# Will this change to a Trainium2 kernel pass its check?

The kernel runs 3 model parts in a row (unet, mamba780, pythia1b) on the 8 cores of one Trainium2 chip. It is written with Tile and Bass and kept as a source tree under src/, which a build step joins into one file. The check builds it, runs it in the instruction-level simulator with the race detector on, and compares the outputs with a reference. The source before the change passes.

## The change

~~~diff
--- a/src/common/consts.py
+++ b/src/common/consts.py
@@ -44,5 +44,7 @@
     v.tensor_reduce(m["sel4"], m["identf"].rearrange("p (g k) -> p k g", g=4), AX.X, ALU.add).then_inc(s.dve)
     v.wait_ge(s.dve, n.dve + 10)
     v.tensor_copy(m["sel4b"], m["sel4"]).then_inc(s.dve)
-    return n._replace(dve=n.dve + 11, pool=n.pool + 11)
+    v.wait_ge(s.pool, n.pool + 10)
+    v.tensor_copy(m["trib"], m["tri"]).then_inc(s.dve)
+    return n._replace(dve=n.dve + 12, pool=n.pool + 11)
 
--- a/src/common/kit.py
+++ b/src/common/kit.py
@@ -17,9 +17,9 @@
         self.pe, self.act, self.dve, self.pool = (tc.alloc_semaphore(f"{n}_at") for n in ("pe", "act", "dve", "pool"))
         self.par = [tc.alloc_semaphore(f"par{i}") for i in range(5)]
         self.ring = [tc.alloc_semaphore(f"ring{i}") for i in range(RING)]
-        self.sent, self.gone = (tc.alloc_semaphore(n) for n in ("sent", "gone"))
+        self.sent, self.gone, self.settled = (tc.alloc_semaphore(n) for n in ("sent", "gone", "settled"))
         self.recv = [tc.alloc_semaphore(f"recv{i}", fresh=True) for i in range(LANES)]
-        self.credit = [tc.alloc_semaphore(f"credit{i}", fresh=True) for i in range(3)]
+        self.credit = [tc.alloc_semaphore(f"credit{i}", fresh=True) for i in range(4)]
 def whole(tensor):
     return tensor[tuple(slice(None) for _ in tensor.shape)]
 class Kit:
--- a/src/mamba/block.py
+++ b/src/mamba/block.py
@@ -1,22 +1,23 @@
 from src.common import exchange
 from src.mamba import handover, out, prenorm, proj, ssd
-def run(kit, n):
-    m, s, g = kit.m, kit.s, kit.nc.gpsimd
+def project(kit, n):
     xg_at = n.dve + 2
     n = prenorm.run(kit, n)
-    n = proj.run(kit, n, xg_at)
+    return proj.run(kit, n, xg_at)
+def scan(kit, n):
+    m, s, g = kit.m, kit.s, kit.nc.gpsimd
     n = ssd.states(kit, n)
     n = ssd.chunk(kit, n, 0, n.pool)
     n = ssd.values(kit, n, 0)
+    first = n.pool
     n = handover.block(kit, n, 2, (1, 2))
-    n = ssd.chunk(kit, n, 1, n.pool - 2)
+    n = ssd.chunk(kit, n, 1, first)
+    n = out.run(kit, n, 2, 7)
     n = ssd.values(kit, n, 1)
-    for b, banks in ((0, (6, 7)), (1, (3, 4)), (3, (6, 7))):
-        n = handover.block(kit, n, b, banks)
-    g.wait_ge(s.pe, n.pe)
-    exchange.grant(kit, 2, [m["Z2"], m["Z0"], m["Z1"]])
-    n = out.run(kit, n, 2, 0)
-    n = ssd.chunk(kit, n, 2, n.pool - 3)
-    n = out.run(kit, n, 0, 1)
-    return out.run(kit, n, 1, 2)
+    for b in (0, 1, 3):
+        n = handover.block(kit, n, b, (1, 2))
+    g.wait_ge(s.act, n.act)
+    exchange.grant(kit, 3, [m["Z0"], m["Z1"]])
+    exchange.grant(kit, 0, [m["GP"]])
+    return n
 
--- a/src/mamba/config.py
+++ b/src/mamba/config.py
@@ -11,5 +11,5 @@
 }
 GA, GO, TV, TP = 0, 12, 15, 27
 ORDER = (2, 0, 1)
-PG, Z, DT, U, WO, END = 33, 39, 45, 51, 57, 58
+PG, Z, DT, U, WO, END = 34, 40, 46, 52, 58, 59
 
--- a/src/mamba/handover.py
+++ b/src/mamba/handover.py
@@ -2,6 +2,7 @@
 from src.mamba.config import COLS
 def block(kit, n, b, banks):
     nc, m, s = kit.nc, kit.m, kit.s
+    a, g = nc.scalar, nc.gpsimd
     y = m["y0n"][:, b, 0:1280].rearrange("p (r x) -> p r x", x=160)
     nc.tensor.wait_ge(s.act, n.act)
     nc.tensor.wait_ge(s.dve, n.dve)
@@ -13,21 +14,20 @@
             mm = nc.tensor.transpose(out, m["G0"][:, 5 * half + k, 128 * b : 128 * b + 128], m["identb"])
         mm.then_inc(s.pe)
     first, second = (kit.psb(i)[:, 0:640].rearrange("p (t k) -> p t k", k=128) for i in banks)
-    nc.scalar.wait_ge(s.pe, n.pe + 1)
-    nc.scalar.copy(y[:, 0:5, 0:128], first).then_inc(s.act)
-    nc.vector.wait_ge(s.pe, n.pe + 2)
-    nc.vector.tensor_copy(y[:, 5:8, 0:128], second[:, 0:3]).then_inc(s.dve)
-    for a in range(2):
-        nc.vector.tensor_copy(y[:, :, 128 + 16 * a : 144 + 16 * a], second[:, 3 + a].rearrange("p (r k) -> p r k", r=8)).then_inc(s.dve)
-    g = nc.gpsimd
-    g.wait_ge(s.act, n.act + 1)
-    g.wait_ge(s.dve, n.dve + 3)
+    a.wait_ge(s.pe, n.pe + 1)
+    a.copy(y[:, 0:5, 0:128], first).then_inc(s.act)
+    a.wait_ge(s.pe, n.pe + 2)
+    a.copy(y[:, 5:8, 0:128], second[:, 0:3]).then_inc(s.act)
+    for i in range(2):
+        a.copy(y[:, :, 128 + 16 * i : 144 + 16 * i], second[:, 3 + i].rearrange("p (r k) -> p r k", r=8)).then_inc(s.act)
+    n = n._replace(pe=n.pe + 2, act=n.act + 4)
     if b == 3:
-        return n._replace(pe=n.pe + 2, act=n.act + 1, dve=n.dve + 3)
+        return n
+    g.wait_ge(s.act, n.act)
     g.tensor_copy(m["y0n"][:, b, 1280:1536], m["y0n"][:, b, 0:256]).then_inc(s.pool)
     g.wait_ge(s.pool, n.pool + 1)
     g.tensor_copy(m["xres"][:, b], m["y0n"][:, b, bass.ds(kit.core["gpsimd"] * COLS, COLS)]).then_inc(s.pool)
-    return n._replace(pe=n.pe + 2, act=n.act + 1, dve=n.dve + 3, pool=n.pool + 2)
+    return n._replace(pool=n.pool + 2)
 def store(kit):
     out = kit.outs[0].rearrange("(b p) c -> p b c", p=128)
     kit.nc.sync.dma_start(out=out, in_=kit.m["y0n"][:, :, 0:1280])
--- a/src/mamba/out.py
+++ b/src/mamba/out.py
@@ -27,7 +27,7 @@
     v.wait_ge(s.pool, n.pool + 1)
     v.wait_ge(s.pe, n.pe + 1)
     v.scalar_tensor_tensor(m["yo"][:, b], ps, r[:, 1:2], m["xres"][:, b], ALU.mult, ALU.add).then_inc(s.dve)
-    g.wait_ge(s.credit[2], 32)
+    g.wait_ge(*((s.credit[2], 32) if b == 2 else (s.credit[3], 16)))
     g.wait_ge(s.dve, n.dve + 3)
     exchange.send(kit, ZLANE[b], m[f"Z{b}"], m["yo"][:, b])
     return n._replace(pe=n.pe + 1, dve=n.dve + 3, pool=n.pool + 1, sent=n.sent + 16)
--- a/src/mamba/plan.py
+++ b/src/mamba/plan.py
@@ -2,6 +2,7 @@
 D = 168064
 S = 5120
 V = 69824
+C = 209312
 ROWS = [
     ("mz", 51200, (128, 12, 392), BF16, U_IN, M_PROJ),
     ("mu", 60608, (128, 12, 384), BF16, U_IN, M_PROJ),
@@ -37,6 +38,8 @@
     ("elr", S + 960, (128, 3, 6), F32, M_PROJ, M_SSD),
     ("dte", S + 1056, (128, 3, 6), F32, M_PROJ, M_SSD),
     ("ec", S + 1152, (128, 3, 6), F32, M_PROJ, M_SSD),
+    ("dAb", C, (128, 2, 18), BF16, M_PROJ, M_SSD),
+    ("trib", C + 96, (128, 128), BF16, U_IN, M_SSD),
     ("vT", S + 1312, (128, 3, 384), BF16, M_PROJ, M_SSD),
     ("vdt", S + 3616, (128, 3, 384), BF16, M_PROJ, M_SSD),
     ("vs", S + 5920, (128, 3, 384), BF16, M_PROJ, M_SSD),
@@ -49,9 +52,9 @@
     ("ys", V + 4352, (128, 3, 400), BF16, M_SSD, M_SSD),
     ("Y2", 40960, (128, 8, 386), BF16, M_PROJ, M_OUT),
     ("Y0", D + 12288, (128, 8, 386), BF16, M_SSD, M_OUT),
-    ("Y1", 60608, (128, 8, 386), BF16, M_SSD, M_OUT),
-    ("xres", 66784, (128, 3, 192), BF16, M_SSD, M_OUT),
-    ("yo", 67936, (128, 3, 192), BF16, M_SSD, M_OUT),
+    ("Y1", D + 18464, (128, 8, 386), BF16, M_SSD, M_OUT),
+    ("xres", C + 352, (128, 3, 192), BF16, M_SSD, M_OUT),
+    ("yo", C + 1504, (128, 3, 192), BF16, M_SSD, M_OUT),
     ("Z2", 27648, (128, 8, 192), BF16, M_OUT, P_LN),
     ("Z0", 30720, (128, 8, 192), BF16, M_OUT, P_LN),
     ("Z1", 0, (128, 8, 192), BF16, M_OUT, P_LN),
--- a/src/mamba/proj.py
+++ b/src/mamba/proj.py
@@ -2,7 +2,7 @@
 from src.common.kit import ACT, ALU
 from src.mamba import prenorm
 from src.mamba.config import DT, PG, U, Z
-PE_END, ACT_END, DVE_END, POOL_END = 22, 26, 29, 3
+PE_END, ACT_END, DVE_END, POOL_END = 22, 26, 32, 3
 Z_PE, Z_ACT, Z_DVE = {2: 4, 0: 6, 1: 8}, {2: 3, 0: 5, 1: 6}, {2: 2, 0: 4, 1: 5}
 Z_BANK = {2: 2, 0: 3, 1: 4}
 def weights(kit, first):
@@ -35,7 +35,9 @@
     for i, bank in enumerate(banks):
         for h in range(3):
             ps = kit.ps[bank][:, 128 * h : 128 * h + 128]
-            nc.tensor.matmul(ps, m["dA"][:, b, 3 * i + h : 3 * i + h + 1].to_broadcast([128, 128]), m["tri"], start=True, stop=False)
+            for half in range(2):
+                col = 6 * b + 3 * i + h
+                nc.tensor.matmul(ps, m["dAb"][:, half, col : col + 1].to_broadcast([128, 128]), m["trib"], start=half == 0, stop=False)
             mm = nc.tensor.matmul(ps, m["identb"], m["fence"], start=False, stop=True)
         mm.then_inc(kit.s.pe)
 def run_pe(kit, n, xg_at):
@@ -65,22 +67,23 @@
         mm = pe.matmul(kit.ps[7][:, part], m["uS"][:, 3, part], m["uS"][:, 4, part], start=True, stop=True)
     mm.then_inc(s.pe)
     turn(kit, 5, 3, (0, 1))
+    tile(kit, 1, m["mu"], 128)
     dve(7)
     flat = m["dA"].rearrange("p b h -> p (b h)")
     pe.matmul(kit.ps[6][:, 0:18], m["tri"], flat, start=True, stop=True)
     pe.matmul(kit.ps[6][:, 32:50], m["onesf"][:, 0:1].to_broadcast([128, 128]), flat, start=True, stop=True).then_inc(s.pe)
-    tile(kit, 1, m["mu"], 128)
     dve(8)
     act(3)
     conv(kit, 2, 0)
     act(6)
+    dve(11)
     decays(kit, (3, 4), 2)
     tile(kit, 0, m["mu"], 256)
     dve(12)
     conv(kit, 1, 1)
     act(21)
     turn(kit, 2, 0, (0, 1, 2))
-    dve(20)
+    dve(23)
     act(11)
     conv(kit, 5, 2)
     act(22)
@@ -98,7 +101,7 @@
         dve(Z_DVE[b])
         a.activation(m["sz"][:, b], kit.ps[Z_BANK[b]][:, 0:384], ACT.Silu, scale=m["rst"][:, b : b + 1]).then_inc(s.act)
     def by_position(group, bank, k):
-        dve(23 + 3 * k)
+        dve(26 + 3 * k)
         a.copy(m["vT"][:, :, 128 * k : 128 * k + 128], kit.psb(bank)[:, 0:384].rearrange("p (b c) -> p b c", b=3)).then_inc(s.act)
     silu_conv(5, 5, 3)
     silu_gate(2)
@@ -116,7 +119,7 @@
     pe(11)
     a.copy(m["pn"].rearrange("p b c -> p (b c)"), kit.psb(5)[:, 0:256]).then_inc(s.act)
     flat = lambda name: m[name].rearrange("p b h -> p (b h)")
-    dve(11)
+    dve(15)
     a.activation(flat("ec"), kit.ps[6][:, 32:50], ACT.Exp).then_inc(s.act)
     a.activation(flat("elr"), flat("lr"), ACT.Exp).then_inc(s.act)
     a.activation(flat("dte"), flat("dte"), ACT.Exp).then_inc(s.act)
@@ -167,23 +170,30 @@
     v.tensor_tensor(m["dA"], m["dt"], m["aneg"].unsqueeze(1).to_broadcast([128, 3, 6]), ALU.mult).then_inc(s.dve)
     scaled(9, 0, 0)
     flat = lambda name: m[name].rearrange("p b h -> p (b h)")
-    pe(12)
+    v.wait_ge(s.dve, n.dve + 7)
+    v.tensor_copy(m["dAb"][:, 0], flat("dA")).then_inc(s.dve)
+    v.wait_ge(s.dve, n.dve + 9)
+    v.tensor_tensor(flat("dx"), flat("dA"), m["dAb"][:, 0], ALU.subtract).then_inc(s.dve)
+    v.wait_ge(s.dve, n.dve + 10)
+    v.tensor_copy(m["dAb"][:, 1], flat("dx")).then_inc(s.dve)
+    scaled(12, 1, 1)
+    pe(13)
     v.tensor_copy(flat("lr"), kit.ps[6][:, 0:18]).then_inc(s.dve)
     v.tensor_scalar_mul(flat("nlr"), kit.ps[6][:, 0:18], -1.0).then_inc(s.dve)
-    v.wait_ge(s.dve, n.dve + 9)
+    v.wait_ge(s.dve, n.dve + 13)
     v.tensor_tensor(flat("dte"), kit.ps[6][:, 32:50], flat("lr"), ALU.subtract).then_inc(s.dve)
-    scaled(13, 1, 1)
     act(14)
     v.tensor_tensor(m["dte"], m["dte"], m["dt"], ALU.mult).then_inc(s.dve)
     links(kit, 2, 0, n.act + 14)
     scaled(17, 0, 2)
-    v.wait_ge(s.dve, n.dve + 13)
+    v.wait_ge(s.dve, n.dve + 16)
     factors(0, 2, 19)
     factors(1, 1, 21)
     factors(2, 5, 22)
 def run_pool(kit, n):
-    kit.nc.gpsimd.wait_ge(kit.s.pe, n.pe + 17)
+    kit.nc.gpsimd.wait_ge(kit.s.pe, n.pe + 20)
     exchange.grant(kit, 1, [kit.m["Y2"], kit.m["Y0"], kit.m["Y1"]])
+    exchange.grant(kit, 2, [kit.m["Z2"]])
     for k in range(3):
         kit.nc.gpsimd.wait_ge(kit.s.act, n.act + (23, 25, 26)[k])
         skip(kit, 2, slice(128 * k, 128 * k + 128), 2 * k, 2)
--- a/src/pythia/block.py
+++ b/src/pythia/block.py
@@ -1,20 +1,26 @@
+from src.mamba import out, ssd
 from src.pythia import attn, ffn, final, norm
-def run(kit, n):
+def project(kit, n):
     ready = n.dve + 24
     n = norm.run(kit, n)
     n = attn.project(kit, n, ready)
-    qkv = n
-    n = ffn.up(kit, n, ready + 16)
+    return ffn.up(kit, n, ready + 16), n
+def attend(kit, n, qkv, values):
     up = n
     n = attn.combine(kit, n, qkv.act, qkv.dve)
-    n = attn.scores(kit, n, n.dve)
+    combined = n.dve
+    n = ssd.chunk(kit, n, 2, values)
+    n = attn.scores(kit, n, combined)
     n = attn.turn(kit, n)
     n = ffn.hidden(kit, n, up.act, up.dve)
     hid = n.act - 1
     n = attn.softmax(kit, n)
+    n = out.run(kit, n, 0, 0)
     ffn.down(kit, hid)
     n = attn.weighted(kit, n)
     n = attn.values(kit, n, n.dve)
-    n = ffn.attended(kit, n, n.dve)
+    mixed = n.dve
+    n = out.run(kit, n, 1, 0)
+    n = ffn.attended(kit, n, mixed)
     return final.run(kit, n)
 
--- a/src/pythia/config.py
+++ b/src/pythia/config.py
@@ -17,5 +17,5 @@
 }
 PARAMS = (("g_a", 16), ("b_a", 16), ("g_m", 16), ("b_m", 16), ("b_o", 16), ("b_down", 16), ("b_up", 8))
 GA, BA, GM, BM, BO, BD, BU = 0, 16, 32, 48, 64, 80, 96
-K, V, QKV, UP, OUT, DOWN, END = 32, 58, 59, 62, 66, 67, 70
+K, V, QKV, UP, OUT, DOWN, END = 32, 33, 59, 62, 66, 67, 71
 
--- a/src/pythia/ffn.py
+++ b/src/pythia/ffn.py
@@ -39,10 +39,10 @@
     return mm
 def down(kit, act):
     pe, m, s = kit.nc.tensor, kit.m, kit.s
-    for load in range(DOWN, DOWN + 3):
+    for load in range(DOWN, DOWN + 4):
         pe.wait_ge(s.ring[load % 8], 16 * (load // 8 + 1))
     pe.wait_ge(s.act, act)
-    rows = [m["pdA"][:, 0], m["pdA"][:, 1], m["pdB"][:, 0]] + [m["pdC"][:, k] for k in range(5)]
+    rows = [m[name][:, k] for name, count in (("pdA", 2), ("pdB", 1), ("pdC", 2), ("pdD", 3)) for k in range(count)]
     for k in range(8):
         product(kit, k, m["hid"][:, k], rows[k], k in (6, 7))
 def attended(kit, n, dve):
--- a/src/pythia/norm.py
+++ b/src/pythia/norm.py
@@ -36,6 +36,7 @@
     v.bn_aggr(st[:, 24:26], st[:, 0:24]).then_inc(s.dve)
     v.wait_ge(s.dve, n.dve + 5)
     v.tensor_scalar_add(st[:, 26:27], st[:, 25:26], EPS).then_inc(s.dve)
+    nc.gpsimd.wait_ge(s.pool, n.pool)
     nc.gpsimd.wait_ge(s.dve, n.dve + 6)
     nc.gpsimd.tensor_tensor(st[:, 27:28], st[:, 26:27], m["mhalf"][R], ALU.pow).then_inc(s.pool)
     rows = kit.ps[4][:, 0:64].rearrange("p (i k) -> p i k", i=2)
--- a/src/pythia/plan.py
+++ b/src/pythia/plan.py
@@ -10,7 +10,8 @@
     ("pwo", 86144, (128, 2, 2048), BF16, M_SSD, P_FF),
     ("pdB", 94336, (128, 1, 2048), BF16, M_SSD, P_FF),
     ("pdA", 51200, (128, 2, 2048), BF16, M_SSD, P_FF),
-    ("pdC", 180352, (128, 5, 2048), BF16, P_LN, P_FF),
+    ("pdC", 60608, (128, 2, 2048), BF16, M_SSD, P_FF),
+    ("pdD", 110720, (128, 3, 2048), BF16, P_AT, P_FF),
     ("prows", C, (128, 128), BF16, U_IN, P_LN),
     ("brow", C + 256, (1, 768), BF16, U_IN, P_QKV),
     ("cs", C + 1792, (128, 2, 32), BF16, U_IN, P_QKV),
@@ -28,7 +29,7 @@
     ("sx", 9600, (32, 8), F32, P_AT, P_AT),
     ("s32", 9632, (128, 32), F32, P_AT, P_AT),
     ("prod", 9760, (128, 2, 32), F32, P_QKV, P_AT),
-    ("lst", 10016, (128, 32), F32, P_LN, P_LN),
+    ("lst", 211968, (128, 32), F32, P_LN, P_LN),
     ("dsb", 10144, (128, 2048), BF16, P_FF, P_FF),
     ("qkvp", T, (128, 3, 256), BF16, P_QKV, P_QKV),
     ("rt", T + 1536, (128, 4, 2, 32), F32, P_QKV, P_QKV),
--- a/src/pythia/weights.py
+++ b/src/pythia/weights.py
@@ -12,7 +12,7 @@
 def rest(kit, name, at):
     m, ins = kit.m, kit.ins
     down = stream.rows(ins["pythia1b_w_down"])
-    src = {"pwo": stream.rows(ins["pythia1b_w_o"]), "pdA": down[:, 0:2], "pdB": down[:, 2:3], "pdC": down[:, 3:8]}
+    src = {"pwo": stream.rows(ins["pythia1b_w_o"]), "pdA": down[:, 0:2], "pdB": down[:, 2:3], "pdC": down[:, 3:5], "pdD": down[:, 5:8]}
     return stream.issue(kit, at, [(m[name], src[name])])
 PARAM_LOADS = len(PARAMS) + 5
 def parameters(kit):
--- a/src/schedule.py
+++ b/src/schedule.py
@@ -1,6 +1,6 @@
 from src.common import consts, exchange, pe, stream
 from src.common.kit import N
-from src.mamba import block, handover, out, prenorm
+from src.mamba import block, handover, out, prenorm, proj
 from src.mamba import plan as mamba_plan
 from src.mamba import weights as mamba_weights
 from src.pythia import block as pythia_block
@@ -10,6 +10,7 @@
 from src.pythia.config import END, K, OUT, V
 from src.unet import attn, conv, intake, output, weights
 from src.unet import plan as unet_plan
+GRANTS = 8
 ROWS = [*consts.ROWS, *unet_plan.ROWS, *mamba_plan.ROWS, *pythia_plan.ROWS]
 def early_loads(kit):
     recv = kit.s.recv
@@ -18,11 +19,11 @@
     mamba_weights.params(kit)
     stream.hold(kit, recv[2], 64)
     pythia_weights.cache(kit, "pK", K)
+    pythia_weights.cache(kit, "pV", V)
     pythia_weights.parameters(kit)
     stream.hold(kit, recv[2], 112)
     mamba_weights.run(kit)
     stream.hold(kit, recv[5], 48)
-    pythia_weights.cache(kit, "pV", V)
     pythia_weights.first(kit)
 def unet(kit, n):
     n = consts.build(kit, n)
@@ -34,31 +35,45 @@
     n = cache.turn(kit, n, range(3), (2, 6))
     n = output.run(kit, n)
     return cache.turn(kit, n, range(3, 6), (2, 6))
+def settle(kit, n):
+    g, s = kit.nc.gpsimd, kit.s
+    for lane, count in ((6, 64), (5, 64), (7, 16), (0, 128)):
+        g.wait_ge(s.recv[lane], count)
+    g.wait_ge(s.sent, n.sent)
+    g.wait_ge(s.gone, 16 * GRANTS)
+    for i in range(8):
+        g.wait_ge(s.ring[i], 16 * ((END - 1 - i) // 8 + 1))
+    g.sem_inc(s.settled, 1)
 def run(kit):
-    g, s = kit.nc.gpsimd, kit.s
-    with kit.tc.tile_critical(name="all"):
+    s, m, done = kit.s, kit.m, {}
+    with kit.tc.tile_critical(name="all", done=done):
         n = unet(kit, N())
         turned = n.pe
         n = norm.setup(kit, n, 4)
         n = prenorm.setup(kit, n)
         pe.warm(kit, 1, 20)
+        n = block.project(kit, n)
         stream.hold(kit, s.pe, turned)
         at = pythia_weights.rest(kit, "pwo", OUT)
         at = pythia_weights.rest(kit, "pdB", at)
-        n = block.run(kit, n)
-        exchange.grant(kit, 0, [kit.m["GP"]])
-        stream.hold(kit, s.pe, n.pe)
-        at = pythia_weights.rest(kit, "pdA", at)
-        pythia_weights.rest(kit, "pdC", at)
-        n = pythia_block.run(kit, n)
-        for lane, count in ((6, 64), (5, 64), (7, 16), (0, 128)):
-            g.wait_ge(s.recv[lane], count)
-        g.wait_ge(s.sent, n.sent)
-        g.wait_ge(s.gone, 112)
-        for i in range(8):
-            g.wait_ge(s.ring[i], 16 * ((END - 1 - i) // 8 + 1))
+        for name, group in (("pdA", 8), ("pdC", 17)):
+            stream.hold(kit, s.pe, n.pe - proj.PE_END + group)
+            at = pythia_weights.rest(kit, name, at)
+        n = block.scan(kit, n)
+        values = n.pool - 4
+        rows = n
+        n, qkv = pythia_block.project(kit, n)
+        stream.hold(kit, s.pe, qkv.pe)
+        pythia_weights.rest(kit, "pdD", at)
+        n = pythia_block.attend(kit, n, qkv, values)
+        settle(kit, n)
+        done[s.act, rows.act] = [m["y0n"]]
+        done[s.pool, rows.pool] = [m["y0n"]]
+        done[s.act, n.act] = done[s.dve, n.dve] = [m["orow"]]
+        done[s.pool, n.pool] = []
+        done[s.settled, 1] = [ap for name, ap in m.items() if name not in ("y0n", "orow")] + kit.ps
     handover.store(kit)
     for b in range(3):
         out.store(kit, b)
-    kit.nc.sync.dma_start(out=kit.outs[2], in_=kit.m["orow"])
+    kit.nc.sync.dma_start(out=kit.outs[2], in_=m["orow"])
 
--- a/src/unet/conv.py
+++ b/src/unet/conv.py
@@ -85,7 +85,7 @@
     n = groupnorm.moments(kit, n._replace(pe=n.pe + 4, act=n.act + 1, dve=at + 1), 0, 2)
     gain, shift = ((G2, B2), (G3, B3))[rnd - 1]
     n = groupnorm.affine(kit, n, m["pc"][:, gain], m["pc"][:, shift], m["aff"][:, rnd], banks[4], EPS, IDLE[rnd - 1])
-    pe_warm.warm(kit, IDLE[rnd - 1], 14)
+    pe_warm.warm(kit, IDLE[rnd - 1], 16)
     g.wait_ge(s.dve, n.dve)
     share.affine(kit, rnd)
     return n._replace(sent=n.sent + (144 if rnd == 2 else 96))
--- a/src/unet/intake.py
+++ b/src/unet/intake.py
@@ -11,25 +11,24 @@
         v.memset(ap, 0.0).then_inc(s.dve)
     nc.tensor.wait_ge(s.pool, consts.IDENT)
     nc.tensor.wait_ge(s.ring[X], 16)
-    for lo, hi, ps in ((0, 128, main), (128, 160, rem)):
+    for lo, hi, ps in ((128, 160, rem), (0, 128, main)):
         for b in range(4):
             mm = nc.tensor.transpose(ps[:, 128 * b : 128 * b + 128], m["xo"][:, b, lo:hi], m["identb"])
         mm.then_inc(s.pe)
-    for group, dst, ps in ((1, m["hs"][:, 0:512], main), (2, m["hr"], rem)):
+    for group, dst, ps in ((1, m["hr"], rem), (2, m["hs"][:, 0:512], main)):
         a.wait_ge(s.pe, n.pe + group)
         a.copy(dst, ps).then_inc(s.act)
     v.wait_ge(s.dve, n.dve + 1)
     v.wait_ge(s.act, n.act + 1)
+    v.bn_stats(m["bn"][0:32, 1, 0:6], m["hr"]).then_inc(s.dve)
+    v.wait_ge(s.act, n.act + 2)
     v.bn_stats(m["bn"][:, 0, 0:6], m["hs"][:, 0:512]).then_inc(s.dve)
-    v.wait_ge(s.act, n.act + 2)
-    v.bn_stats(m["bn"][0:32, 1, 0:6], m["hr"]).then_inc(s.dve)
-    for count, send in ((1, share.main), (2, share.rem)):
-        g.wait_ge(s.act, n.act + count)
-        for i in range(2):
-            send(kit, 0, i)
-    n = n._replace(pe=n.pe + 2, act=n.act + 2, dve=n.dve + 5, sent=n.sent + 64)
-    n = groupnorm.moments(kit, n, 0, 1)
-    return groupnorm.moments(kit, n, 1, 1)
+    g.wait_ge(s.act, n.act + 2)
+    share.rem(kit, 0, 0)
+    share.main(kit, 0, 0)
+    n = n._replace(pe=n.pe + 2, act=n.act + 2, dve=n.dve + 5, sent=n.sent + 32)
+    n = groupnorm.moments(kit, n, 1, 1)
+    return groupnorm.moments(kit, n, 0, 1)
 def parameters(kit, n):
     nc, m, s = kit.nc, kit.m, kit.s
     v, k = nc.vector, len(PARAMS)
@@ -64,9 +63,11 @@
     n = groupnorm.affine(kit, n, m["pc"][:, G1], m["pc"][:, B1], m["aff"][:, 0], kit.ps[7][:, 256:264], EPS, 1)
     g.wait_ge(s.dve, n.dve)
     share.affine(kit, 0)
+    share.rem(kit, 0, 1)
+    share.main(kit, 0, 1)
     kit.core["gpsimd"] = g.partition_id()
-    n = head_parameters(kit, n._replace(sent=n.sent + 32))
-    pe_warm.warm(kit, 1, 14)
+    n = head_parameters(kit, n._replace(sent=n.sent + 64))
+    pe_warm.warm(kit, 1, 20)
     n = share.normalize(kit, n, 0)
     n = share.silu(kit, n, 0)
     g.wait_ge(s.dve, n.dve)
--- a/src/unet/weights.py
+++ b/src/unet/weights.py
@@ -22,6 +22,8 @@
 def convs(kit):
     begin(kit)
     conv(kit, "c1", C1)
+    for lane in range(3):
+        stream.hold(kit, kit.s.recv[lane], 32)
     conv(kit, "c2", C2)
 def heads(kit, name, at):
     core, loads = kit.core["sync"], []
~~~

## Review

The diff moves Y1, xres and yo in src/mamba/plan.py, adds dAb and trib, and brings in a new base C = 209312. Which bytes and phases does each Mamba tile in that file hold?

~~~text
$ cat -n src/mamba/plan.py | sed -n '1,64p'
1	from src.common.arena import BF16, F32, M_OUT, M_PRE, M_PROJ, M_SSD, P_LN, U_AT, U_IN, U_O
2	D = 168064
3	S = 5120
4	V = 69824
5	ROWS = [
6	    ("mz", 51200, (128, 12, 392), BF16, U_IN, M_PROJ),
7	    ("mu", 60608, (128, 12, 384), BF16, U_IN, M_PROJ),
8	    ("mpg", V, (128, 12, 256), BF16, U_IN, M_PROJ),
9	    ("mwo", 76928, (128, 24, 192), BF16, U_IN, M_OUT),
10	    ("G0", 30720, (128, 10, 512), BF16, U_O, M_SSD),
11	    ("y0n", D, (128, 4, 1536), BF16, M_SSD, M_OUT),
12	    ("xg", D + 12288, (128, 12, 384), BF16, M_PRE, M_PROJ),
13	    ("up", D + 21504, (128, 5, 388), BF16, M_PROJ, M_PROJ),
14	    ("uS", D + 25408, (128, 5, 384), BF16, M_PROJ, M_SSD),
15	    ("sz", D + 29248, (128, 3, 384), BF16, M_PROJ, M_SSD),
16	    ("rbc", D + 31552, (128, 384), F32, M_PRE, M_PROJ),
17	    ("t1", D + 33088, (128, 384), F32, M_SSD, M_SSD),
18	    ("yb", D + 34624, (128, 384), BF16, M_SSD, M_SSD),
19	    ("sqb", 40960, (128, 10, 384), BF16, M_PRE, M_PRE),
20	    ("dup", D, (128, 384), BF16, M_PRE, M_PRE),
21	    ("dg", 0, (128, 20, 128), BF16, M_PRE, M_PROJ),
22	    ("mrows", 50560, (128, 128), BF16, U_IN, M_PRE),
23	    ("pm", S, (128, 36), F32, M_PRE, M_SSD),
24	    ("rst", S + 160, (128, 3), F32, M_PRE, M_PROJ),
25	    ("mrs", S + 192, (128, 3, 2), F32, M_OUT, M_OUT),
26	    ("dtb", 50816, (128, 6), BF16, U_IN, M_PROJ),
27	    ("alog", 50848, (128, 6), BF16, U_IN, M_PROJ),
28	    ("skp", 50880, (128, 6), BF16, U_IN, M_SSD),
29	    ("aneg", S + 320, (128, 6), F32, M_PRE, M_PROJ),
30	    ("wts", S + 352, (128, 10), BF16, M_PRE, M_PRE),
31	    ("dx", S + 384, (128, 3, 6), F32, M_PROJ, M_PROJ),
32	    ("dl", S + 480, (128, 3, 6), F32, M_PROJ, M_PROJ),
33	    ("dt", S + 576, (128, 3, 6), F32, M_PROJ, M_SSD),
34	    ("dA", S + 672, (128, 3, 6), F32, M_PROJ, M_SSD),
35	    ("lr", S + 768, (128, 3, 6), F32, M_PROJ, M_SSD),
36	    ("nlr", S + 864, (128, 3, 6), F32, M_PROJ, M_SSD),
37	    ("elr", S + 960, (128, 3, 6), F32, M_PROJ, M_SSD),
38	    ("dte", S + 1056, (128, 3, 6), F32, M_PROJ, M_SSD),
39	    ("ec", S + 1152, (128, 3, 6), F32, M_PROJ, M_SSD),
40	    ("vT", S + 1312, (128, 3, 384), BF16, M_PROJ, M_SSD),
41	    ("vdt", S + 3616, (128, 3, 384), BF16, M_PROJ, M_SSD),
42	    ("vs", S + 5920, (128, 3, 384), BF16, M_PROJ, M_SSD),
43	    ("fd", S + 8224, (128, 6, 128), BF16, M_PROJ, M_SSD),
44	    ("lk", 47136, (128, 2, 6, 128), BF16, M_PROJ, M_SSD),
45	    ("vde", V, (128, 2, 384), BF16, M_SSD, M_SSD),
46	    ("pn", V + 1536, (128, 2, 128), BF16, M_SSD, M_SSD),
47	    ("gT", V + 2048, (128, 3, 128), BF16, M_SSD, M_SSD),
48	    ("H", V + 2816, (128, 2, 384), BF16, M_SSD, M_SSD),
49	    ("ys", V + 4352, (128, 3, 400), BF16, M_SSD, M_SSD),
50	    ("Y2", 40960, (128, 8, 386), BF16, M_PROJ, M_OUT),
51	    ("Y0", D + 12288, (128, 8, 386), BF16, M_SSD, M_OUT),
52	    ("Y1", 60608, (128, 8, 386), BF16, M_SSD, M_OUT),
53	    ("xres", 66784, (128, 3, 192), BF16, M_SSD, M_OUT),
54	    ("yo", 67936, (128, 3, 192), BF16, M_SSD, M_OUT),
55	    ("Z2", 27648, (128, 8, 192), BF16, M_OUT, P_LN),
56	    ("Z0", 30720, (128, 8, 192), BF16, M_OUT, P_LN),
57	    ("Z1", 0, (128, 8, 192), BF16, M_OUT, P_LN),
58	]
~~~

src/mamba/plan.py places xres at 209664 to 210816 and yo at 210816 to 211968 once C is 209312, and keeps mrs at an S offset, ys, gT and H at V offsets and Y0 at a D offset. The diff now runs ssd.chunk with index 2 (block 1 by ORDER) and out.run for 0 and 1 inside attend. Which Pythia tiles, by offset and phase, lie on those bytes?

~~~text
$ cat -n src/pythia/plan.py | sed -n '1,56p'
1	from src.common.arena import BF16, F32, M_SSD, P_AT, P_END, P_FF, P_LN, P_QKV, U_IN, U_O
2	C = 206848
3	T = 40960
4	ROWS = [
5	    ("pK", 86144, (128, 24, 256), BF16, U_IN, U_O),
6	    ("pV", 98432, (128, 24, 256), BF16, U_IN, P_AT),
7	    ("pqkv", 110720, (128, 16, 768), BF16, U_IN, P_QKV),
8	    ("pup", 135296, (128, 16, 1024), BF16, U_IN, P_FF),
9	    ("KT", 15360, (128, 24, 2, 128), BF16, U_O, P_AT),
10	    ("pwo", 86144, (128, 2, 2048), BF16, M_SSD, P_FF),
11	    ("pdB", 94336, (128, 1, 2048), BF16, M_SSD, P_FF),
12	    ("pdA", 51200, (128, 2, 2048), BF16, M_SSD, P_FF),
13	    ("pdC", 180352, (128, 5, 2048), BF16, P_LN, P_FF),
14	    ("prows", C, (128, 128), BF16, U_IN, P_LN),
15	    ("brow", C + 256, (1, 768), BF16, U_IN, P_QKV),
16	    ("cs", C + 1792, (128, 2, 32), BF16, U_IN, P_QKV),
17	    ("pp", C + 1920, (128, 112), F32, U_O, P_END),
18	    ("xh", 3072, (128, 12, 32), F32, P_LN, P_LN),
19	    ("xs", 4608, (128, 12, 32), BF16, P_LN, P_END),
20	    ("hA", 5376, (128, 16, 32), BF16, P_LN, P_QKV),
21	    ("hM", 6400, (128, 16, 32), BF16, P_LN, P_FF),
22	    ("qT", 7424, (128, 2, 32), BF16, P_QKV, P_AT),
23	    ("qkvT", 7552, (128, 6, 32), F32, P_QKV, P_AT),
24	    ("sall", 8320, (32, 132), F32, P_QKV, P_AT),
25	    ("pr", 8864, (32, 132), F32, P_AT, P_AT),
26	    ("pTb", 9408, (128, 32), BF16, P_AT, P_AT),
27	    ("mixT", 9472, (128, 2, 32), BF16, P_AT, P_FF),
28	    ("sx", 9600, (32, 8), F32, P_AT, P_AT),
29	    ("s32", 9632, (128, 32), F32, P_AT, P_AT),
30	    ("prod", 9760, (128, 2, 32), F32, P_QKV, P_AT),
31	    ("lst", 10016, (128, 32), F32, P_LN, P_LN),
32	    ("dsb", 10144, (128, 2048), BF16, P_FF, P_FF),
33	    ("qkvp", T, (128, 3, 256), BF16, P_QKV, P_QKV),
34	    ("rt", T + 1536, (128, 4, 2, 32), F32, P_QKV, P_QKV),
35	    ("upS", T + 2560, (128, 1024), BF16, P_FF, P_FF),
36	    ("pre", T + 4608, (128, 8, 32), F32, P_FF, P_FF),
37	    ("hid", T + 5632, (128, 8, 32), BF16, P_FF, P_FF),
38	    ("part", T + 6144, (128, 16, 24), BF16, P_END, P_END),
39	    ("fin", T + 6912, (128, 16, 24), BF16, P_END, P_END),
40	    ("orow", T, (24, 2048), BF16, P_END, P_END),
41	    ("bsum", C + 2368, (128, 16), F32, U_O, P_END),
42	    ("GP", 33792, (128, 8, 384), BF16, P_LN, P_END),
43	]
~~~

src/pythia/plan.py puts xs at 4608 to 5376, live from P_LN to P_END, and mrs of src/mamba/plan.py at 5312 to 5336 lies inside it, while hA from 5376 covers Mamba's decay tiles. Both out.run for blocks 0 and 1 now follow pythia norm. What does src/mamba/out.py write to mrs, and what does it read?

~~~text
$ cat -n src/mamba/out.py | sed -n '1,50p'
1	from src.common import exchange
2	from src.common.kit import ALU, AX
3	from src.common.arena import F32
4	from src.mamba.config import COLS, EPS, WO
5	from src.mamba.ssd import LANE
6	GATHERED = {2: 32, 0: 32, 1: 144}
7	ZLANE = {2: 5, 0: 6, 1: 7}
8	def run(kit, n, b, bank):
9	    nc, m, s = kit.nc, kit.m, kit.s
10	    v, pe, g = nc.vector, nc.tensor, nc.gpsimd
11	    Y, r, ps = m[f"Y{b}"], m["mrs"][:, b], kit.ps[bank][:, 0:COLS]
12	    v.wait_ge(s.recv[LANE[b]], GATHERED[b])
13	    sums = Y[:, :, 384:386].bitcast(F32).rearrange("p r one -> p (r one)")
14	    v.tensor_reduce(r[:, 0:1], sums, AX.X, ALU.add).then_inc(s.dve)
15	    v.wait_ge(s.dve, n.dve + 1)
16	    v.tensor_scalar(r[:, 0:1], r[:, 0:1], 1.0 / 3072.0, EPS, ALU.mult, ALU.add).then_inc(s.dve)
17	    g.wait_ge(s.dve, n.dve + 2)
18	    g.tensor_tensor(r[:, 1:2], r[:, 0:1], m["mhalf"], ALU.pow).then_inc(s.pool)
19	    pe.wait_ge(s.recv[LANE[b]], GATHERED[b])
20	    pe.wait_ge(s.ring[WO % 8], 16 * (WO // 8 + 1))
21	    pe.wait_ge(s.dve, n.dve)
22	    pe.wait_ge(s.act, n.act)
23	    for k in range(24):
24	        lhs = Y[:, k // 3, 128 * (k % 3) : 128 * (k % 3) + 128]
25	        mm = pe.matmul(ps, lhs, m["mwo"][:, k], start=k == 0, stop=k == 23)
26	    mm.then_inc(s.pe)
27	    v.wait_ge(s.pool, n.pool + 1)
28	    v.wait_ge(s.pe, n.pe + 1)
29	    v.scalar_tensor_tensor(m["yo"][:, b], ps, r[:, 1:2], m["xres"][:, b], ALU.mult, ALU.add).then_inc(s.dve)
30	    g.wait_ge(s.credit[2], 32)
31	    g.wait_ge(s.dve, n.dve + 3)
32	    exchange.send(kit, ZLANE[b], m[f"Z{b}"], m["yo"][:, b])
33	    return n._replace(pe=n.pe + 1, dve=n.dve + 3, pool=n.pool + 1, sent=n.sent + 16)
34	def store(kit, b):
35	    kit.nc.sync.dma_start(out=kit.outs[1][128 * b : 128 * b + 128], in_=kit.m[f"Z{b}"].rearrange("p r c -> p (r c)"))
~~~

The Pythia plan showed Mamba tiles with low offsets under hA, hM and xs, labelled from P_LN, and under qkvT, labelled from P_QKV. The diff calls ssd.chunk with index 2 after attn.combine. Which of those tiles does src/mamba/ssd.py read or write in chunk, and which counts does it wait for?

~~~text
$ cat -n src/mamba/ssd.py | sed -n '1,80p'
1	from src.common import exchange
2	from src.common.arena import F32
3	from src.common.kit import ACT, ALU
4	from src.mamba import proj
5	from src.mamba.config import GO, ORDER
6	LANE = {2: 3, 0: 4, 1: 2}
7	INSIDE, BEFORE, DECAY, TURNED = (0, 5, 0), (3, None, 3), (None, (1, 2), (1, 2)), (4, 4, 6)
8	def wide(col):
9	    return col.unsqueeze(2).to_broadcast([128, 6, 64])
10	def heads(ap):
11	    return ap.rearrange("p (h e) -> p h e", h=6)
12	def states(kit, n):
13	    nc, m, s = kit.nc, kit.m, kit.s
14	    v = nc.vector
15	    nc.tensor.wait_ge(s.act, n.act)
16	    nc.tensor.wait_ge(s.dve, n.dve)
17	    for b in range(2):
18	        mm = nc.tensor.matmul(kit.ps[6 + b][:, 0:384], m["pn"][:, b], m["vde"][:, b], start=True, stop=True)
19	    mm.then_inc(s.pe)
20	    v.wait_ge(s.pe, n.pe + 1)
21	    v.tensor_tensor(heads(m["t1"]), heads(kit.ps[6][:, 0:384]), wide(m["ec"][:, 1]), ALU.mult).then_inc(s.dve)
22	    v.wait_ge(s.dve, n.dve + 1)
23	    v.tensor_tensor(m["H"][:, 1], m["t1"], kit.ps[7][:, 0:384], ALU.add).then_inc(s.dve)
24	    nc.scalar.wait_ge(s.dve, n.dve + 1)
25	    nc.scalar.copy(m["H"][:, 0], kit.ps[6][:, 0:384]).then_inc(s.act)
26	    return n._replace(pe=n.pe + 1, act=n.act + 1, dve=n.dve + 2)
27	def values(kit, n, b):
28	    g, m, s = kit.nc.gpsimd, kit.m, kit.s
29	    g.tensor_tensor(heads(m["vdt"][:, b]), heads(m["vT"][:, b]), wide(m["dt"][:, b]), ALU.mult).then_inc(s.pool)
30	    proj.skip(kit, b, slice(0, 384), 0, 6)
31	    return n._replace(pool=n.pool + 2)
32	def quadratic(kit, n, i, values_at, links_at):
33	    nc, m, s = kit.nc, kit.m, kit.s
34	    pe, b = nc.tensor, ORDER[i]
35	    inside = kit.ps[INSIDE[i]][:, 0:384]
36	    pe.wait_ge(s.pool, values_at)
37	    pe.wait_ge(s.dve, links_at)
38	    pe.matmul(inside, m["identb"], m["vs"][:, b], start=True, stop=False)
39	    for h in range(6):
40	        part = slice(64 * h, 64 * h + 64)
41	        mm = pe.matmul(inside[:, part], m["lk"][:, i % 2, h], m["vdt"][:, b, part], start=False, stop=h == 5)
42	    mm.then_inc(s.pe)
43	    if b:
44	        pe.matmul(kit.ps[BEFORE[i]][:, 0:384], m["uS"][:, 4, 128 * b : 128 * b + 128], m["H"][:, b - 1], start=True, stop=True).then_inc(s.pe)
45	def gated(kit, n, i, groups):
46	    v, m, s = kit.nc.vector, kit.m, kit.s
47	    b = ORDER[i]
48	    inside = kit.ps[INSIDE[i]][:, 0:384]
49	    v.wait_ge(s.pe, groups[-1])
50	    if b:
51	        v.tensor_tensor(heads(m["t1"]), heads(kit.ps[BEFORE[i]][:, 0:384]), wide(m["elr"][:, b]), ALU.mult).then_inc(s.dve)
52	        v.wait_ge(s.dve, n.dve + 1)
53	        v.tensor_tensor(m["t1"], m["t1"], inside, ALU.add).then_inc(s.dve)
54	        v.wait_ge(s.dve, n.dve + 2)
55	        v.tensor_tensor(m["yb"], m["t1"], m["sz"][:, b], ALU.mult).then_inc(s.dve)
56	    else:
57	        v.tensor_tensor(m["yb"], inside, m["sz"][:, b], ALU.mult).then_inc(s.dve)
58	    return n._replace(dve=n.dve + (3 if b else 1))
59	def chunk(kit, n, i, values_at):
60	    nc, m, s = kit.nc, kit.m, kit.s
61	    pe, v, g, b = nc.tensor, nc.vector, nc.gpsimd, ORDER[i]
62	    if i:
63	        pe.wait_ge(s.act, n.act)
64	        pe.wait_ge(s.dve, n.dve)
65	        proj.decays(kit, DECAY[i], b)
66	        kit.nc.scalar.wait_ge(s.dve, n.dve)
67	        proj.fades(kit, n, b, (1, 2), DECAY[i])
68	        proj.links(kit, b, i % 2, n.act)
69	        n = n._replace(pe=n.pe + 2, act=n.act + 6, dve=n.dve + 6)
70	    quadratic(kit, n, i, values_at, n.dve)
71	    groups = [n.pe + 1, n.pe + 2] if b else [n.pe + 1]
72	    n = gated(kit, n, i, groups)._replace(pe=groups[-1])
73	    ys = m["ys"][:, i]
74	    nc.scalar.wait_ge(s.dve, n.dve)
75	    nc.scalar.activation(m["t1"], m["yb"], ACT.Square, accum_out=ys[:, 384:386].bitcast(F32)).then_inc(s.act)
76	    pe.wait_ge(s.dve, n.dve)
77	    ps = kit.psb(TURNED[i])
78	    for k in range(3):
79	        mm = pe.transpose(ps[:, 128 * k : 128 * k + 128], m["yb"][:, 128 * k : 128 * k + 128], m["identb"])
80	    mm.then_inc(s.pe)
~~~

src/mamba/ssd.py lines 32 to 72 show chunk 2, block 1 by ORDER in the diff, reading vs, vdt, elr and sz, while out.py line 14 writes mrs. By both plans elr, vdt and mrs lie at bytes that hA, prod and xs also hold. How does src/common/arena.py, imported by both plans, turn offsets and phases into memory and release it?

~~~text
$ cat -n src/common/arena.py | sed -n '1,60p'
1	from concourse import mybir
2	F32, BF16 = mybir.dt.float32, mybir.dt.bfloat16
3	BASE, TOTAL = 16512, 212800
4	SIZE = {F32: 4, BF16: 2}
5	(U_IN, U_C1, U_C2, U_QKV, U_AT, U_O, M_PRE, M_PROJ, M_SSD, M_OUT, P_LN, P_QKV, P_AT, P_FF, P_END) = range(15)
6	def nbytes(shape, dtype):
7	    n = SIZE[dtype]
8	    for d in shape[1:]:
9	        n *= d
10	    return -(-n // 32) * 32
11	def check(rows):
12	    for i, (name, off, shape, dtype, first, last) in enumerate(rows):
13	        end = off + nbytes(shape, dtype)
14	        assert off % 32 == 0 and end <= TOTAL, (name, off, end)
15	        for other, o, s, d, f, l in rows[:i]:
16	            apart = o >= end or off >= o + nbytes(s, d) or f > last or first > l
17	            assert apart and other != name, f"{name} meets {other}"
18	def place(nc, rows):
19	    check(rows)
20	    nc.alloc_sbuf_tensor("arena", [128, TOTAL], mybir.dt.uint8)
21	    return {n: nc.alloc_sbuf_tensor_at(n, list(s), d, offset=BASE + o)[:] for n, o, s, d, _, _ in rows}
22	def banks(nc):
23	    return [nc.alloc_psum_tensor(f"bank{i}", [128, 512], F32)[:] for i in range(8)]
~~~

src/common/arena.py lines 11 to 21 show fixed addresses with no release: phases only feed an assertion, so run order alone separates xs, hA and prod from mrs, elr and vdt. Which lines of src/ touch these tiles, plus hM, nlr, lr and lst, and on which engine where the line names it?

~~~text
$ grep -rnE '"(xs|hA|hM|lst|prod|elr|nlr|vdt|mrs|xh|qkvT)"\]|flat\("(elr|lr|nlr)"\)|def (fades|links|decays)' src
src/mamba/proj.py:33:def decays(kit, banks, b):
src/mamba/proj.py:121:    a.activation(flat("elr"), flat("lr"), ACT.Exp).then_inc(s.act)
src/mamba/proj.py:130:def fades(kit, n, b, groups, banks):
src/mamba/proj.py:135:            bias = m["nlr"][:, b, 3 * i + h : 3 * i + h + 1]
src/mamba/proj.py:137:def links(kit, b, slot, act):
src/mamba/proj.py:154:        for b, dst, f in ((0, m["vde"][:, 0], "dte"), (1, m["vde"][:, 1], "dte"), (2, m["vdt"][:, 2], "dt")):
src/mamba/proj.py:171:    v.tensor_copy(flat("lr"), kit.ps[6][:, 0:18]).then_inc(s.dve)
src/mamba/proj.py:172:    v.tensor_scalar_mul(flat("nlr"), kit.ps[6][:, 0:18], -1.0).then_inc(s.dve)
src/mamba/proj.py:174:    v.tensor_tensor(flat("dte"), kit.ps[6][:, 32:50], flat("lr"), ALU.subtract).then_inc(s.dve)
src/mamba/ssd.py:29:    g.tensor_tensor(heads(m["vdt"][:, b]), heads(m["vT"][:, b]), wide(m["dt"][:, b]), ALU.mult).then_inc(s.pool)
src/mamba/ssd.py:41:        mm = pe.matmul(inside[:, part], m["lk"][:, i % 2, h], m["vdt"][:, b, part], start=False, stop=h == 5)
src/mamba/ssd.py:51:        v.tensor_tensor(heads(m["t1"]), heads(kit.ps[BEFORE[i]][:, 0:384]), wide(m["elr"][:, b]), ALU.mult).then_inc(s.dve)
src/mamba/out.py:11:    Y, r, ps = m[f"Y{b}"], m["mrs"][:, b], kit.ps[bank][:, 0:COLS]
src/pythia/norm.py:20:    x, st = m["Z2"].rearrange("p r c -> p (r c)")[R], m["lst"][R]
src/pythia/norm.py:30:    nc.scalar.copy(m["xs"], raw.rearrange("p (t k) -> p t k", k=32)).then_inc(s.act)
src/pythia/norm.py:51:    v.tensor_tensor(m["xh"], m["xs"], rows[:, 0:1].to_broadcast([128, 12, 32]), ALU.subtract).then_inc(s.dve)
src/pythia/norm.py:53:    v.tensor_tensor(m["xh"], m["xh"], rows[:, 1:2].to_broadcast([128, 12, 32]), ALU.mult).then_inc(s.dve)
src/pythia/norm.py:58:            v.tensor_scalar(m[name][:, t], m["xh"][:, t % 12], g, b, ALU.mult, ALU.add).then_inc(s.dve)
src/pythia/final.py:12:        pe.matmul(ps[:, lo:hi], m["identb"], m["xs"][:, lo % 12 : lo % 12 + hi - lo, FIRST:], start=lo == 0, stop=False)
src/pythia/attn.py:15:            pe.matmul(ps[g], m["hA"][:, t], m["pqkv"][:, t, a:b], start=t < 4, stop=t >= 12 and t % 4 != 0)
src/pythia/attn.py:43:    v.tensor_copy(m["qkvT"].rearrange("p k t -> p (k t)"), ps).then_inc(s.dve)
src/pythia/attn.py:46:    v.tensor_tensor(m["prod"], m["qkvT"][:, 0:2], m["qkvT"][:, 2:4], ALU.mult).then_inc(s.dve)
src/pythia/attn.py:58:        mm = pe.matmul(kit.ps[6][0:32, 256:257], m["prod"][:, e], m["onesf"][:, 0:1], start=e == 0, stop=e == 1)
src/pythia/attn.py:95:    v.tensor_tensor(m["prod"], m["qkvT"][:, 4:6], new.unsqueeze(1).to_broadcast([128, 2, 32]), ALU.mult).then_inc(s.dve)
src/pythia/attn.py:111:    nc.vector.tensor_tensor(m["mixT"][:, :, FIRST:], mix[:, :, FIRST:], m["prod"][:, :, FIRST:], ALU.add).then_inc(s.dve)
src/pythia/ffn.py:13:            mm = pe.matmul(kit.ps[(3, 7)[i]][g], m["hM"][:, t], m["pup"][:, t, 512 * i : 512 * i + 512], start=t < 4, stop=t >= 12)
~~~

The grep showed that attn.py line 46 writes prod, norm and attn write others, ffn.py line 13 reads hM, and norm.py line 58 writes names by loop; it named no hA writer directly. vdt[:, 1] starts at 8736 + 768 = 9504 and prod at 9760. Which function and engine write prod, and is it ahead of ssd.chunk?

~~~text
$ cat -n src/pythia/attn.py | sed -n '8,66p'
8	    for load in range(QKV, QKV + 3):
9	        pe.wait_ge(s.ring[load % 8], 16 * (load // 8 + 1))
10	    pe.wait_ge(s.par[4], 16 * PARAM_LOADS)
11	    for t in range(16):
12	        pe.wait_ge(s.dve, ready - 15 + t)
13	        g = slice(32 * (t % 4), 32 * (t % 4) + 32)
14	        for ps, a, b in halves:
15	            pe.matmul(ps[g], m["hA"][:, t], m["pqkv"][:, t, a:b], start=t < 4, stop=t >= 12 and t % 4 != 0)
16	    for ps, a, b in halves:
17	        mm = pe.matmul(ps[0:32], m["ones"][0:1, 0:32], m["brow"][:, a:b], start=False, stop=True)
18	    mm.then_inc(s.pe)
19	    qk = kit.ps[5].rearrange("p (i e) -> p i e", i=2)
20	    lo, hi = qk[:, :, 0:32], qk[:, :, 32:64]
21	    cos, sin = (m["cs"][:, i : i + 1].to_broadcast([128, 2, 32]) for i in range(2))
22	    v.wait_ge(s.pe, n.pe + 1)
23	    for i, (a, b) in enumerate(((lo, cos), (hi, sin), (hi, cos), (lo, sin))):
24	        v.tensor_tensor(m["rt"][:, i], a, b, ALU.mult).then_inc(s.dve)
25	    v.tensor_copy(m["qkvp"][:, 0:2, 64:256], qk[:, :, 64:256]).then_inc(s.dve)
26	    v.wait_ge(s.dve, n.dve + 4)
27	    v.tensor_tensor(m["qkvp"][:, 0:2, 0:32], m["rt"][:, 0], m["rt"][:, 1], ALU.subtract).then_inc(s.dve)
28	    v.tensor_tensor(m["qkvp"][:, 0:2, 32:64], m["rt"][:, 2], m["rt"][:, 3], ALU.add).then_inc(s.dve)
29	    nc.scalar.wait_ge(s.pe, n.pe + 1)
30	    nc.scalar.copy(m["qkvp"][:, 2], kit.ps[6][:, 0:256]).then_inc(s.act)
31	    return n._replace(pe=n.pe + 1, act=n.act + 1, dve=n.dve + 7)
32	def combine(kit, n, act, dve):
33	    nc, m, s = kit.nc, kit.m, kit.s
34	    v = nc.vector
35	    flat, ps = m["qkvp"].rearrange("p k e -> p (k e)"), kit.ps[4][:, 0:192]
36	    nc.tensor.wait_ge(s.act, act)
37	    nc.tensor.wait_ge(s.dve, dve)
38	    for i in range(6):
39	        mm = nc.tensor.matmul(ps[:, 32 * i : 32 * i + 32], flat[:, 128 * i : 128 * i + 128], m["sel4b"], start=True, stop=True)
40	    mm.then_inc(s.pe)
41	    v.wait_ge(s.pe, n.pe + 1)
42	    v.tensor_copy(m["qT"], ps[:, 0:64].rearrange("p (e t) -> p e t", e=2)).then_inc(s.dve)
43	    v.tensor_copy(m["qkvT"].rearrange("p k t -> p (k t)"), ps).then_inc(s.dve)
44	    v.memset(m["s32"], 0.0).then_inc(s.dve)
45	    v.wait_ge(s.dve, n.dve + 2)
46	    v.tensor_tensor(m["prod"], m["qkvT"][:, 0:2], m["qkvT"][:, 2:4], ALU.mult).then_inc(s.dve)
47	    return n._replace(pe=n.pe + 1, dve=n.dve + 4)
48	def scores(kit, n, dve):
49	    nc, m, s = kit.nc, kit.m, kit.s
50	    pe, out = nc.tensor, kit.ps[5][:, 0:32]
51	    pe.wait_ge(s.dve, dve - 3)
52	    for b in range(24):
53	        t = FIRST + b
54	        for e in range(2):
55	            pe.matmul(out[:, t : t + 1], m["KT"][:, b, e], m["qT"][:, e, t : t + 1], start=e == 0, stop=e == 1)
56	    pe.wait_ge(s.dve, dve)
57	    for e in range(2):
58	        mm = pe.matmul(kit.ps[6][0:32, 256:257], m["prod"][:, e], m["onesf"][:, 0:1], start=e == 0, stop=e == 1)
59	    mm.then_inc(s.pe)
60	    return n._replace(pe=n.pe + 1)
61	def turn(kit, n):
62	    nc, m, s = kit.nc, kit.m, kit.s
63	    v = nc.vector
64	    v.wait_ge(s.pe, n.pe)
65	    v.tensor_copy(m["s32"][:, FIRST:], kit.ps[5][:, FIRST:32]).then_inc(s.dve)
66	    nc.tensor.wait_ge(s.dve, n.dve + 1)
~~~

The grep pointed to norm.py lines 20 to 58 for xs, xh and the loop that writes by name. Open hazards there: elr and nlr under hA, pm under xs, and vT under hM while Pool may still read it. Which rows are written, on which engine, and after which waits?

~~~text
$ cat -n src/pythia/norm.py | sed -n '8,66p'
8	    nc.tensor.wait_ge(s.par[4], 16 * PARAM_LOADS)
9	    nc.tensor.wait_ge(s.dve, n.dve)
10	    nc.tensor.wait_ge(s.act, n.act)
11	    params.turn(kit, m["prows"][0:104], kit.psb(bank)[:, 0:104]).then_inc(s.pe)
12	    nc.vector.wait_ge(s.pe, n.pe + 1)
13	    nc.vector.tensor_copy(m["pp"][:, 0:104], kit.psb(bank)[:, 0:104]).then_inc(s.dve)
14	    nc.vector.wait_ge(s.dve, n.dve + 1)
15	    nc.vector.tensor_tensor(m["bsum"], m["pp"][:, BO : BO + 16], m["pp"][:, BD : BD + 16], ALU.add).then_inc(s.dve)
16	    return n._replace(pe=n.pe + 1, dve=n.dve + 2)
17	def run(kit, n):
18	    nc, m, s = kit.nc, kit.m, kit.s
19	    v, pe = nc.vector, nc.tensor
20	    x, st = m["Z2"].rearrange("p r c -> p (r c)")[R], m["lst"][R]
21	    for engine in (v, pe):
22	        engine.wait_ge(s.recv[5], 64)
23	    raw = kit.psb(3)[:, 0:384]
24	    pe.wait_ge(s.dve, n.dve)
25	    pe.wait_ge(s.act, n.act)
26	    for t in range(12):
27	        mm = pe.transpose(raw[:, 32 * t : 32 * t + 32], x[:, 128 * t : 128 * t + 128], m["identb"][R, R])
28	    mm.then_inc(s.pe)
29	    nc.scalar.wait_ge(s.pe, n.pe + 1)
30	    nc.scalar.copy(m["xs"], raw.rearrange("p (t k) -> p t k", k=32)).then_inc(s.act)
31	    for i in range(3):
32	        v.bn_stats(st[:, 6 * i : 6 * i + 6], x[:, 512 * i : 512 * i + 512]).then_inc(s.dve)
33	    v.wait_ge(s.dve, n.dve + 1)
34	    v.tensor_copy(st[:, 18:24], st[:, 0:6]).then_inc(s.dve)
35	    v.wait_ge(s.dve, n.dve + 4)
36	    v.bn_aggr(st[:, 24:26], st[:, 0:24]).then_inc(s.dve)
37	    v.wait_ge(s.dve, n.dve + 5)
38	    v.tensor_scalar_add(st[:, 26:27], st[:, 25:26], EPS).then_inc(s.dve)
39	    nc.gpsimd.wait_ge(s.dve, n.dve + 6)
40	    nc.gpsimd.tensor_tensor(st[:, 27:28], st[:, 26:27], m["mhalf"][R], ALU.pow).then_inc(s.pool)
41	    rows = kit.ps[4][:, 0:64].rearrange("p (i k) -> p i k", i=2)
42	    for i, col in enumerate((24, 27)):
43	        if i:
44	            pe.wait_ge(s.pool, n.pool + 1)
45	        else:
46	            pe.wait_ge(s.dve, n.dve + 5)
47	        mm = pe.matmul(rows[:, i], st[:, col : col + 1].to_broadcast([32, 128]), m["identf"][R, R], start=True, stop=True)
48	    mm.then_inc(s.pe)
49	    v.wait_ge(s.act, n.act + 1)
50	    v.wait_ge(s.pe, n.pe + 2)
51	    v.tensor_tensor(m["xh"], m["xs"], rows[:, 0:1].to_broadcast([128, 12, 32]), ALU.subtract).then_inc(s.dve)
52	    v.wait_ge(s.dve, n.dve + 7)
53	    v.tensor_tensor(m["xh"], m["xh"], rows[:, 1:2].to_broadcast([128, 12, 32]), ALU.mult).then_inc(s.dve)
54	    v.wait_ge(s.dve, n.dve + 8)
55	    for name, gain, shift in (("hA", GA, BA), ("hM", GM, BM)):
56	        for t in range(16):
57	            g, b = (m["pp"][:, i + t : i + t + 1] for i in (gain, shift))
58	            v.tensor_scalar(m[name][:, t], m["xh"][:, t % 12], g, b, ALU.mult, ALU.add).then_inc(s.dve)
59	    return n._replace(pe=n.pe + 2, act=n.act + 1, dve=n.dve + 40, pool=n.pool + 1)
~~~

Line 46 of attn.py puts prod on the vector engine in combine, ahead of ssd.chunk in the diff, and norm.py line 58 writes sixteen rows of hA and hM there. The earlier grep listed nlr at proj.py line 135 inside fades, which chunk 2 calls. What do fades and links read, and on which engine?

~~~text
$ cat -n src/mamba/proj.py | sed -n '128,164p'
128	    by_position(21, 1, 1)
129	    by_position(22, 5, 2)
130	def fades(kit, n, b, groups, banks):
131	    a, m, s = kit.nc.scalar, kit.m, kit.s
132	    for i in range(2):
133	        a.wait_ge(s.pe, n.pe + groups[i])
134	        for h in range(3):
135	            bias = m["nlr"][:, b, 3 * i + h : 3 * i + h + 1]
136	            a.activation(m["fd"][:, 3 * i + h], kit.ps[banks[i]][:, 128 * h : 128 * h + 128], ACT.Exp, bias=bias).then_inc(s.act)
137	def links(kit, b, slot, act):
138	    v, m, s = kit.nc.vector, kit.m, kit.s
139	    for h in range(6):
140	        v.wait_ge(s.act, act + 1 + h)
141	        v.tensor_tensor(m["lk"][:, slot, h], m["fd"][:, h], m["gT"][:, b], ALU.mult).then_inc(s.dve)
142	def run_dve(kit, n):
143	    nc, m, s = kit.nc, kit.m, kit.s
144	    v = nc.vector
145	    pe, act = (lambda k: v.wait_ge(s.pe, n.pe + k)), (lambda k: v.wait_ge(s.act, n.act + k))
146	    def scaled(group, bank, k):
147	        pe(group)
148	        v.tensor_tensor(m["up"][:, k, 3:387], kit.ps[bank][:, 0:384], m["rbc"], ALU.mult).then_inc(s.dve)
149	    def step(b):
150	        pe(Z_PE[b])
151	        v.scalar_tensor_tensor(m["dx"][:, b], kit.ps[Z_BANK[b]][:, 384:390], m["rst"][:, b : b + 1], m["dtb"], ALU.mult, ALU.add).then_inc(s.dve)
152	    def factors(k, bank, group):
153	        pe(group)
154	        for b, dst, f in ((0, m["vde"][:, 0], "dte"), (1, m["vde"][:, 1], "dte"), (2, m["vdt"][:, 2], "dt")):
155	            out = dst[:, 128 * k : 128 * k + 128].rearrange("p (h e) -> p h e", h=2)
156	            val = kit.psb(bank)[:, 128 * b : 128 * b + 128].rearrange("p (h e) -> p h e", h=2)
157	            v.tensor_tensor(out, val, m[f][:, b, 2 * k : 2 * k + 2].unsqueeze(2).to_broadcast([128, 2, 64]), ALU.mult).then_inc(s.dve)
158	    act(1)
159	    scaled(1, 0, 3)
160	    step(2)
161	    scaled(3, 1, 4)
162	    step(0)
163	    step(1)
164	    act(9)
~~~

Lines 130 to 136 of proj.py show the scalar engine using nlr as the Exp bias in chunk 2, after hA has covered it, and vdt is read by PE after prod covered it. Does lib/concourse name a check on reads of overwritten memory or on non-finite numbers?

~~~text
$ grep -rnE '[Nn]on-?finite|isfinite|isnan|require_finite|uninit|[Uu]nwritten|stale|another tensor|poison|clobber|overwritten' lib/concourse
(library or docs, not printed)
~~~

The grep in lib/concourse pointed to default_simulator.py line 239, a require_finite field, and to 0xFF poison in owned_host_bytes_rust.pyi; the lines shown gave no rule on a read through a tensor whose bytes another tensor overwrote. What do default_simulator.py and its neighbours say of such an aliasing read and of require_finite?

~~~text
$ grep -rnE 'require_finite|_[Aa]lias.*[Rr]ead|[Ww]rong tensor|other tensor|different tensor|another tensor|last.writer|uninitiali[sz]ed|NotOwned|use.after|detect_[a-z_]+:|nan_check|[Rr]ead.of.(un|sbuf|psum)' lib/concourse
(library or docs, not printed)
~~~

The grep pointed to timeline_sim.py lines 173 to 197, fields on finite values and on uninitialized reads with defaults of True; the lines shown named no rule for aliasing reads. How do these lines define what each field checks, and do they cover a read of bytes that another tensor wrote?

~~~text
$ cat -n lib/concourse/timeline_sim.py | sed -n '160,215p'
(library or docs, not printed)
~~~

Lines 160 to 215 of timeline_sim.py answer in part: CoreConfig has require_finite and check_uninitialized_reads default to True and detect_race_conditions to None, but how bytes overwritten through another tensor are treated is not stated there. Which outcome does the run give for the scalar engine's nlr read in chunk 2?

## Verdict

1. The change runs Pythia's norm, project and combine before ssd.chunk for block 1 and out.run for blocks 0 and 1. Before, block.run finished those first. arena.py lines 11 to 21 check phase labels and fixed addresses, never run order, and the labels still call nlr M_SSD and hA P_LN.
2. nlr begins at 5120 + 864 = 5984; block 1 starts 24 bytes on, at 6008 to 6032. hA starts at 5376 with 64 bytes a row, so rows 9 and 10 cover it. norm.py line 58 writes all sixteen rows. ssd.py line 67 then calls fades, whose Exp bias at proj.py line 135 reads nlr. Fires; waits order it without restoring it.
3. Later, elr (ssd.py line 51) lies under hA, and vdt[:, 1] from 9504 lies under prod at 9760 (attn.py line 46). Fires; NaN is likely if the run got that far.
4. mrs at 5312 lies in xs; final.py line 12 reads columns from FIRST, value unread: open, weighed lower.
5. vT under hM: the new Pool wait on n.pool in norm.py precedes pow, which gates xh and hM. Closed. pm under xs, the ring counts, proj counts, credits, done and U-Net rows above 209312 were not opened: open.
6. The first corrupted read, nlr, weighs most: its bytes are hA's, likely reported there before any comparison.

Forecast: bad read.

## The check

~~~text
tile_stack_unet_mamba780_pythia1b.py: 36 modules, 1820 lines
E   concourse.bass_interp.WorkerFailure: Worker process crashed during simulation: 1 (exit code 1), 2 (exit code 1), 3 (exit code 1), 4 (exit code 1), 5 (exit code 1), 6 (exit code 1), 7 (exit code 1), 8 (exit code 1)
E   Worker 1 raised RuntimeError: Attempt to read data for sbuf tensor timed_kernel/nlr_172 (id: 85) accessed memory that's potentially conflicting with
E     - timed_kernel/hA_212 (debug: Some(OpDebugInfo(OpDebugInfoData { op_name: None, tensorizer_id: None, filename: Some("tile_stack_unet_mamba780_pythia1b.py"), lineno: Some(24), bass_funcname: Some("common_arena__place"), kernel_name: Some("test_tile_stack_unet_mamba780_pythia1b:timed_kernel"), 
E    [len(self.mem_ids) = 147]
E   caused by RuntimeError: in instruction I-2469: OpDebugInfo(OpDebugInfoData { op_name: None, tensorizer_id: None, filename: Some("tile_stack_unet_mamba780_pythia1b.py"), lineno: Some(469), bass_funcname: Some("mamba_proj__fades"), kernel_name: Some("test_tile_stack_unet_mamba780_pythia1b:timed_kernel"), 
E   (The other workers' errors are in this exception's `raised`, and on stderr.)
1 failed
~~~

## Finding the cause

The run reported that fades reads nlr over bytes of hA, as the lines of both plans put them. One cure would be free bytes for the Mamba tiles that chunk 2 and the later out.run still read. Which rows of src/unet, outside those two plans, use high offsets?

~~~text
$ grep -rnE '^ *\("[A-Za-z0-9_]+", [^"]*\(([0-9]+|.*), (BF16|F32), [UMP]_|"pm"\]|^[A-Z] = |^FIRST|FIRST =|^R = ' src/unet
src/unet/plan.py:2:D = 168064
src/unet/plan.py:3:E = D + 24576
src/unet/plan.py:5:    ("c1", 0, (128, 30, 160), BF16, U_IN, U_C1),
src/unet/plan.py:6:    ("c2", 9600, (128, 30, 160), BF16, U_IN, U_C2),
src/unet/plan.py:7:    ("G", 19200, (128, 10, 512), BF16, U_IN, U_QKV),
src/unet/plan.py:8:    ("wq", 30720, (128, 10, 256), BF16, U_IN, U_QKV),
src/unet/plan.py:9:    ("wk", 35840, (128, 10, 256), BF16, U_IN, U_QKV),
src/unet/plan.py:10:    ("wv", 40960, (128, 10, 256), BF16, U_IN, U_QKV),
src/unet/plan.py:11:    ("wo", 46080, (128, 10, 160), BF16, U_IN, U_O),
src/unet/plan.py:12:    ("xo", 49280, (128, 4, 160), BF16, U_IN, U_C2),
src/unet/plan.py:13:    ("hp", D, (128, 10, 516), BF16, U_IN, U_QKV),
src/unet/plan.py:14:    ("Gm", D + 10336, (128, 8, 640), BF16, U_QKV, U_O),
src/unet/plan.py:15:    ("hs", 29440, (128, 640), BF16, U_IN, U_O),
src/unet/plan.py:16:    ("hr", D + 21824, (32, 512), BF16, U_IN, U_O),
src/unet/plan.py:17:    ("hx", D + 22848, (128, 10, 128), BF16, U_QKV, U_QKV),
src/unet/plan.py:18:    ("x2", E + 864, (128, 512), F32, U_C2, U_O),
src/unet/plan.py:19:    ("x2r", E + 2912, (32, 512), F32, U_C2, U_O),
src/unet/plan.py:20:    ("rp", E + 4960, (128, 512), F32, U_C1, U_O),
src/unet/plan.py:21:    ("urow", E + 7008, (6, 160), BF16, U_IN, U_IN),
src/unet/plan.py:22:    ("crow1", E + 7328, (2, 160), BF16, U_IN, U_C1),
src/unet/plan.py:23:    ("crow2", E + 7648, (1, 160), BF16, U_IN, U_C2),
src/unet/plan.py:24:    ("urow_o", E + 7968, (1, 160), BF16, U_IN, U_O),
src/unet/plan.py:25:    ("hrow", E + 8288, (30, 128), BF16, U_IN, U_IN),
src/unet/plan.py:26:    ("pc", E + 8544, (128, 6, 2), F32, U_IN, U_C2),
src/unet/plan.py:27:    ("ph", E + 8608, (128, 30), F32, U_IN, U_IN),
src/unet/plan.py:28:    ("po", E + 8736, (128, 3, 2), F32, U_IN, U_AT),
src/unet/plan.py:29:    ("bn", E + 8768, (128, 2, 12), F32, U_IN, U_C2),
src/unet/plan.py:30:    ("mv", E + 8864, (128, 2, 3), F32, U_IN, U_C2),
src/unet/plan.py:31:    ("gs", E + 8896, (4, 4), F32, U_IN, U_C2),
src/unet/plan.py:32:    ("aff", E + 8928, (128, 3, 2, 2), F32, U_IN, U_C2),
src/unet/plan.py:33:    ("AF", E + 8992, (128, 3, 10, 2), F32, U_IN, U_QKV),
src/unet/plan.py:34:    ("q", 0, (128, 640), BF16, U_QKV, U_AT),
src/unet/plan.py:35:    ("km", 1280, (128, 2, 512), BF16, U_QKV, U_AT),
src/unet/plan.py:36:    ("va", 3328, (128, 4, 256), BF16, U_QKV, U_AT),
src/unet/plan.py:37:    ("p", 5376, (128, 4, 512), BF16, U_AT, U_AT),
src/unet/plan.py:38:    ("pT", 9472, (128, 4, 512), BF16, U_AT, U_AT),
src/unet/plan.py:39:    ("mixn", 13568, (128, 5, 128), BF16, U_AT, U_O),
src/unet/plan.py:40:    ("smax", 14848, (128, 40), F32, U_AT, U_AT),
~~~

In src/common, which rows of consts, placed in the same arena, reach past offset 203456, and do any lie at 212096 and above, where the two plans end with lst at 211968 plus 128 bytes?

~~~text
$ grep -rnE '^ *\("[A-Za-z0-9_]+", .*(BF16|F32), |^[A-Z] = ' src/common
src/common/consts.py:5:    ("identf", OFF, (128, 128), F32, U_IN, P_END),
src/common/consts.py:6:    ("identb", OFF + 512, (128, 128), BF16, U_IN, P_END),
src/common/consts.py:7:    ("tri", OFF + 768, (128, 128), F32, U_IN, P_END),
src/common/consts.py:8:    ("fence", OFF + 1280, (128, 128), BF16, U_IN, P_END),
src/common/consts.py:9:    ("ones", OFF + 1536, (128, 128), BF16, U_IN, P_END),
src/common/consts.py:10:    ("onesf", OFF + 1792, (128, 32), F32, U_IN, P_END),
src/common/consts.py:11:    ("sel4", OFF + 1920, (128, 32), F32, U_IN, P_END),
src/common/consts.py:12:    ("sel4b", OFF + 3168, (128, 32), BF16, U_IN, P_END),
src/common/consts.py:13:    ("mhalf", OFF + 2048, (128, 1), F32, U_IN, P_END),
src/common/consts.py:14:    ("indm", OFF + 2080, (128, 4), F32, U_IN, U_C2),
src/common/consts.py:15:    ("indr", OFF + 2112, (32, 4), F32, U_IN, U_C2),
src/common/consts.py:16:    ("back", OFF + 2144, (4, 2, 128), F32, U_IN, U_C2),
~~~

hA covers nlr and elr, xs covers pm and mrs, and prod and s32 cover part of vdt block 1. Where in src/ are pm, the token offset FIRST, s32, sx, sall, pr and mixT read or written, so that each tile still used in chunk 2 or out.run can be told apart?

~~~text
$ grep -rnE '"(pm|s32|sx|sall|pr|pTb|mixT|sqb|dt|vs|vT|gT|skp|fd)"\]|FIRST = |FIRST, |^R = |R =' src
src/mamba/proj.py:105:        a.copy(m["vT"][:, :, 128 * k : 128 * k + 128], kit.psb(bank)[:, 0:384].rearrange("p (b c) -> p b c", b=3)).then_inc(s.act)
src/mamba/proj.py:118:    a.copy(m["gT"].rearrange("p b t -> p (b t)"), kit.ps[7][:, 0:384]).then_inc(s.act)
src/mamba/proj.py:139:            a.activation(m["fd"][:, 3 * i + h], kit.ps[banks[i]][:, 128 * h : 128 * h + 128], ACT.Exp, bias=bias).then_inc(s.act)
src/mamba/proj.py:144:        v.tensor_tensor(m["lk"][:, slot, h], m["fd"][:, h], m["gT"][:, b], ALU.mult).then_inc(s.dve)
src/mamba/proj.py:168:    v.scalar_tensor_tensor(m["dt"], m["dx"], 0.0, m["dl"], ALU.max, ALU.add).then_inc(s.dve)
src/mamba/proj.py:170:    v.tensor_tensor(m["dA"], m["dt"], m["aneg"].unsqueeze(1).to_broadcast([128, 3, 6]), ALU.mult).then_inc(s.dve)
src/mamba/proj.py:186:    v.tensor_tensor(m["dte"], m["dte"], m["dt"], ALU.mult).then_inc(s.dve)
src/mamba/proj.py:201:    m, f = kit.m, kit.m["skp"][:, head : head + count].unsqueeze(2).to_broadcast([128, count, 64])
src/mamba/proj.py:203:    kit.nc.gpsimd.tensor_tensor(heads(m["vs"][:, b, cols]), heads(m["vT"][:, b, cols]), f, ALU.mult).then_inc(kit.s.pool)
src/mamba/config.py:13:ORDER = (2, 0, 1)
src/mamba/ssd.py:29:    g.tensor_tensor(heads(m["vdt"][:, b]), heads(m["vT"][:, b]), wide(m["dt"][:, b]), ALU.mult).then_inc(s.pool)
src/mamba/ssd.py:38:    pe.matmul(inside, m["identb"], m["vs"][:, b], start=True, stop=False)
src/mamba/ssd.py:84:        v.tensor_scalar_mul(ys[:, part], ps[:, part], m["pm"][:, GO + k : GO + k + 1]).then_inc(s.dve)
src/mamba/prenorm.py:19:    v.tensor_copy(m["pm"][:, 0:35], kit.psb(7)[:, 0:35]).then_inc(s.dve)
src/mamba/prenorm.py:26:            v.tensor_scalar_mul(m["dg"][:, 4 * k + j], m["identb"], m["pm"][:, col : col + 1]).then_inc(s.dve)
src/mamba/prenorm.py:37:    a.activation(m["sqb"][:, 5:10], x[:, 5:10], ACT.Square).then_inc(s.act)
src/mamba/prenorm.py:38:    v.tensor_tensor(m["sqb"][:, 0:5], x[:, 0:5], x[:, 0:5], ALU.mult).then_inc(s.dve)
src/mamba/prenorm.py:43:        v.tensor_scalar_mul(m["xg"][:, t], x[:, t % 10] if t < 11 else m["dup"], m["pm"][:, GA + t : GA + t + 1]).then_inc(s.dve)
src/mamba/prenorm.py:51:            mm = pe.matmul(ss[:, b : b + 1], m["sqb"][:, t, 128 * b : 128 * b + 128], m["wts"][:, t : t + 1], start=t == 0, stop=t == 9)
src/pythia/norm.py:5:R = slice(96, 128)
src/pythia/config.py:2:TILES, TOK, FIRST, SEQS, PAST, FF = 16, 32, 8, 24, 128, 1024
src/pythia/attn.py:2:from src.pythia.config import FIRST, QKV, V
src/pythia/attn.py:44:    v.memset(m["s32"], 0.0).then_inc(s.dve)
src/pythia/attn.py:65:    v.tensor_copy(m["s32"][:, FIRST:], kit.ps[5][:, FIRST:32]).then_inc(s.dve)
src/pythia/attn.py:67:    nc.tensor.transpose(kit.ps[6][0:32, 0:128], m["s32"], m["identf"]).then_inc(s.pe)
src/pythia/attn.py:69:    v.tensor_copy(m["sall"][:, 0:128], kit.ps[6][0:32, 0:128]).then_inc(s.dve)
src/pythia/attn.py:70:    v.tensor_copy(m["sall"][:, 128:129], kit.ps[6][0:32, 256:257]).then_inc(s.dve)
src/pythia/attn.py:74:    v, sx, p = nc.vector, m["sx"], m["pr"][:, 0:129]
src/pythia/attn.py:76:    v.tensor_reduce(sx[:, 0:1], m["sall"][:, 0:129], AX.X, ALU.max, negate=True).then_inc(s.dve)
src/pythia/attn.py:80:    nc.scalar.activation(p, m["sall"][:, 0:129], ACT.Exp, bias=sx[:, 1:2], scale=0.0625, accum_out=sx[:, 2:3]).then_inc(s.act)
src/pythia/attn.py:91:    pe.transpose(pt, m["pr"][:, 0:128], m["identf"][0:32, 0:32])
src/pythia/attn.py:92:    pe.matmul(new, m["pr"][:, 128:129].to_broadcast([32, 128]), m["identf"][0:32, 0:32], start=True, stop=True).then_inc(s.pe)
src/pythia/attn.py:94:    v.tensor_copy(m["pTb"], pt).then_inc(s.dve)
src/pythia/attn.py:96:    v.memset(m["mixT"], 0.0).then_inc(s.dve)
src/pythia/attn.py:106:            mm = nc.tensor.matmul(mix[:, at : at + 1], m["pV"][:, b, 128 * e : 128 * e + 128], m["pTb"][:, FIRST + b : FIRST + b + 1], start=True, stop=True)
src/pythia/attn.py:111:    nc.vector.tensor_tensor(m["mixT"][:, :, FIRST:], mix[:, :, FIRST:], m["prod"][:, :, FIRST:], ALU.add).then_inc(s.dve)
src/pythia/ffn.py:2:from src.pythia.config import BU, DOWN, FIRST, OUT, UP
src/pythia/ffn.py:33:    nc.scalar.activation(m["sx"][:, 4:5], m["mhalf"][0:32], ACT.Exp).then_inc(s.act)
src/pythia/ffn.py:54:        mm = product(kit, 8 + e, m["mixT"][:, e], m["pwo"][:, e], True)
~~~

The greps listed rows up to E + 8992 plus its size in src/unet and up to OFF + 3168 in src/common, and the two plans end at lst, 212096; pm is read at ssd.py line 84. ffn.py line 33 writes sx, 9600, inside vdt block 1: which function holds it, after which waits?

~~~text
$ cat -n src/pythia/ffn.py | sed -n '6,66p'
6	    pe = nc.tensor
7	    for load in range(UP, UP + 4):
8	        pe.wait_ge(s.ring[load % 8], 16 * (load // 8 + 1))
9	    for t in range(16):
10	        pe.wait_ge(s.dve, ready - 15 + t)
11	        g = slice(32 * (t % 4), 32 * (t % 4) + 32)
12	        for i in range(2):
13	            mm = pe.matmul(kit.ps[(3, 7)[i]][g], m["hM"][:, t], m["pup"][:, t, 512 * i : 512 * i + 512], start=t < 4, stop=t >= 12)
14	    mm.then_inc(s.pe)
15	    nc.vector.wait_ge(s.pe, n.pe + 1)
16	    nc.vector.tensor_copy(m["upS"][:, 0:512], kit.ps[3]).then_inc(s.dve)
17	    nc.scalar.wait_ge(s.pe, n.pe + 1)
18	    nc.scalar.copy(m["upS"][:, 512:1024], kit.ps[7]).then_inc(s.act)
19	    return n._replace(pe=n.pe + 1, act=n.act + 1, dve=n.dve + 1)
20	def hidden(kit, n, act, dve):
21	    nc, m, s = kit.nc, kit.m, kit.s
22	    ps = kit.ps[1][:, 0:256]
23	    nc.tensor.wait_ge(s.act, act)
24	    nc.tensor.wait_ge(s.dve, dve)
25	    for k in range(8):
26	        mm = nc.tensor.matmul(ps[:, 32 * k : 32 * k + 32], m["upS"][:, 128 * k : 128 * k + 128], m["sel4b"], start=True, stop=True)
27	    mm.then_inc(s.pe)
28	    bias = m["pp"][:, BU : BU + 8].unsqueeze(2).to_broadcast([128, 8, 32])
29	    nc.vector.wait_ge(s.pe, n.pe + 1)
30	    nc.vector.tensor_tensor(m["pre"], ps.rearrange("p (k t) -> p k t", k=8), bias, ALU.add).then_inc(s.dve)
31	    nc.scalar.wait_ge(s.dve, n.dve + 1)
32	    nc.scalar.activation(m["hid"], m["pre"], ACT.Gelu_apprx_tanh).then_inc(s.act)
33	    nc.scalar.activation(m["sx"][:, 4:5], m["mhalf"][0:32], ACT.Exp).then_inc(s.act)
34	    return n._replace(pe=n.pe + 1, act=n.act + 2, dve=n.dve + 1)
35	def product(kit, i, lhs, rhs, last):
36	    g = slice(32 * (i % 4), 32 * (i % 4) + 32)
37	    for k, bank in enumerate(BANKS):
38	        mm = kit.nc.tensor.matmul(kit.ps[bank][g], lhs, rhs[:, 512 * k : 512 * k + 512], start=i < 4, stop=last)
39	    return mm
40	def down(kit, act):
41	    pe, m, s = kit.nc.tensor, kit.m, kit.s
42	    for load in range(DOWN, DOWN + 4):
43	        pe.wait_ge(s.ring[load % 8], 16 * (load // 8 + 1))
44	    pe.wait_ge(s.act, act)
45	    rows = [m[name][:, k] for name, count in (("pdA", 2), ("pdB", 1), ("pdC", 2), ("pdD", 3)) for k in range(count)]
46	    for k in range(8):
47	        product(kit, k, m["hid"][:, k], rows[k], k in (6, 7))
48	def attended(kit, n, dve):
49	    nc, m, s = kit.nc, kit.m, kit.s
50	    pe = nc.tensor
51	    pe.wait_ge(s.ring[OUT % 8], 16 * (OUT // 8 + 1))
52	    pe.wait_ge(s.dve, dve)
53	    for e in range(2):
54	        mm = product(kit, 8 + e, m["mixT"][:, e], m["pwo"][:, e], True)
55	    mm.then_inc(s.pe)
56	    for k, bank in enumerate(BANKS):
57	        out = m["dsb"][:, 512 * k : 512 * k + 512]
58	        engine = (nc.vector, nc.scalar)[k % 2]
59	        engine.wait_ge(s.pe, n.pe + 1)
60	        (nc.scalar.copy(out, kit.ps[bank]).then_inc(s.act) if k % 2 else nc.vector.tensor_copy(out, kit.ps[bank]).then_inc(s.dve))
61	    for c in range(16):
62	        if c % 4 == 0:
63	            pe.wait_ge(*((s.act, n.act + c // 8 + 1) if c // 4 % 2 else (s.dve, n.dve + c // 8 + 1)))
64	        mm = pe.matmul(kit.ps[4][:, 32 * c : 32 * c + 32], m["dsb"][:, 128 * c : 128 * c + 128], m["sel4b"], start=True, stop=True)
65	    mm.then_inc(s.pe)
66	    nc.vector.wait_ge(s.pe, n.pe + 2)
~~~

The free bytes depend on the value of OFF in consts, and TOTAL is 212800 by arena.py line 3. Does OFF leave the range from 212096 to 212480 untouched, so that pm, mrs, nlr and elr fit there?

~~~text
$ grep -rnE 'OFF\b.*=|alloc_sbuf_tensor' src
src/common/arena.py:20:    nc.alloc_sbuf_tensor("arena", [128, TOTAL], mybir.dt.uint8)
src/common/arena.py:21:    return {n: nc.alloc_sbuf_tensor_at(n, list(s), d, offset=BASE + o)[:] for n, o, s, d, _, _ in rows}
src/common/consts.py:3:OFF = 203616
~~~

ffn.py line 33 is in hidden, on the scalar engine after its wait for a DVE count at line 31, and hidden is called after chunk 2, so sx may stay. OFF is 203616, so consts end at 206848. The range 212096 to 212480 holds none of the listed rows. Does moving pm, mrs, nlr, elr, prod and s32 cure the read?

The message names fades (proj.py, the Exp bias) reading nlr over bytes of hA. attend in src/pythia/block.py now calls ssd.chunk for block 1 after norm.run. norm.py line 59 wrote hA at 5376 to 6400, over nlr block 1 at 6008 to 6032 and elr block 1 at 6104 to 6128. The same reordering exposes pm, from 5120, read at ssd.py line 84, under xs at 4608 to 5376, and vdt block 1, at 9504 to 10272, under prod at 9760 and s32 at 9632, both written in combine ahead of chunk 2. mrs, at 5312, lies in xs too. The arena's assertion compares phase labels, which the change left as before for these tiles, so the build stayed silent.

~~~diff
--- a/src/mamba/plan.py
+++ b/src/mamba/plan.py
@@ -21,9 +21,9 @@
     ("dup", D, (128, 384), BF16, M_PRE, M_PRE),
     ("dg", 0, (128, 20, 128), BF16, M_PRE, M_PROJ),
     ("mrows", 50560, (128, 128), BF16, U_IN, M_PRE),
-    ("pm", S, (128, 36), F32, M_PRE, M_SSD),
+    ("pm", C + 2784, (128, 36), F32, M_PRE, M_SSD),
     ("rst", S + 160, (128, 3), F32, M_PRE, M_PROJ),
-    ("mrs", S + 192, (128, 3, 2), F32, M_OUT, M_OUT),
+    ("mrs", C + 2944, (128, 3, 2), F32, M_OUT, M_OUT),
     ("dtb", 50816, (128, 6), BF16, U_IN, M_PROJ),
     ("alog", 50848, (128, 6), BF16, U_IN, M_PROJ),
     ("skp", 50880, (128, 6), BF16, U_IN, M_SSD),
@@ -34,8 +34,8 @@
     ("dt", S + 576, (128, 3, 6), F32, M_PROJ, M_SSD),
     ("dA", S + 672, (128, 3, 6), F32, M_PROJ, M_SSD),
     ("lr", S + 768, (128, 3, 6), F32, M_PROJ, M_SSD),
-    ("nlr", S + 864, (128, 3, 6), F32, M_PROJ, M_SSD),
-    ("elr", S + 960, (128, 3, 6), F32, M_PROJ, M_SSD),
+    ("nlr", C + 2976, (128, 3, 6), F32, M_PROJ, M_SSD),
+    ("elr", C + 3072, (128, 3, 6), F32, M_PROJ, M_SSD),
     ("dte", S + 1056, (128, 3, 6), F32, M_PROJ, M_SSD),
     ("ec", S + 1152, (128, 3, 6), F32, M_PROJ, M_SSD),
     ("dAb", C, (128, 2, 18), BF16, M_PROJ, M_SSD),
--- a/src/pythia/plan.py
+++ b/src/pythia/plan.py
@@ -27,8 +27,8 @@
     ("pTb", 9408, (128, 32), BF16, P_AT, P_AT),
     ("mixT", 9472, (128, 2, 32), BF16, P_AT, P_FF),
     ("sx", 9600, (32, 8), F32, P_AT, P_AT),
-    ("s32", 9632, (128, 32), F32, P_AT, P_AT),
-    ("prod", 9760, (128, 2, 32), F32, P_QKV, P_AT),
+    ("s32", 3328, (128, 32), F32, P_AT, P_AT),
+    ("prod", 3072, (128, 2, 32), F32, P_QKV, P_AT),
     ("lst", 211968, (128, 32), F32, P_LN, P_LN),
     ("dsb", 10144, (128, 2048), BF16, P_FF, P_FF),
     ("qkvp", T, (128, 3, 256), BF16, P_QKV, P_QKV),
~~~

The check likely passes: chunk 2 reads nlr, elr, pm and vdt block 1 from bytes that no Pythia tile writes before it. A remaining risk is a count, a bank or another overlap in the reordered code that has not been read.

~~~text
tile_stack_unet_mamba780_pythia1b.py: 36 modules, 1820 lines
E   concourse.bass_interp.WorkerRaceCondition: Worker process crashed during simulation: 1 (exit code 1), 2 (exit code 1), 3 (exit code 1), 4 (exit code 1), 5 (exit code 1), 6 (exit code 1), 7 (exit code 1), 8 (exit code 1)
E   Worker 1 raised bass_rust.PsumBankConflict: PSUM bank conflict (core 0): PE WRITE(bank6) and the earlier DVE READ(bank6) both use PSUM bank 6, partitions 0-31, and nothing orders them: the earlier instruction is DVE instruction #318 and engine PE is only synchronized with DVE instructions through #317. Two engines may not access one 2048-byte PSUM bank within the same 32-partition quadrant at the same time, reads included and whether or not their bytes overlap (here partitions 0-127 on DVE and 0-31 on PE): the bank is one single-ported RAM per partition and the hardware does not arbitrate. On trn2 the NEFF runs to completion and NRT reports TRAINIUM_NC_ERROR_TYPE_PSUM_COLLISION (NRT_EXEC_COMPLETED_WITH_ERR, code 1004), a colliding read can return corrupted data and a colliding Activation or DVE write is mostly dropped; measured for every pairing of a PE write, an Activation read or write and a DVE read or write in one block, clean across quadrants and across banks. Order the two with a semaphore wait, or put them on different banks. (neuron-cc's scheduler fences such pairs, in a 
E   Prior Instruction I-2511 : DVE TensorScalarPtr wait:S[pe_at]>=110 out=[dt.bfloat16@timed_kernel/ys_187_set+800:[[1200, 128], [1, 128]]] in=[dt.bfloat16@bank6_set:[[1024, 128], [1, 128]], dt.float32@timed_kernel/pm_159_set+12:[[36, 128], [1, 1]]] op0=AluOpType.mult reverse0=False op1=AluOpType.bypass reverse1=False apply_transpose=False is_tensor_scalar_addr=False is_scalar_tensor_tensor=False is_tensor_tensor_scan=False negate_second_output=False  update:S[dve_at]++1 layer=timed_kernel
E   Current Instruction I-2568 :  PE Matmult wait:S[dve_at]>=308 out=[dt.float32@bank6_set+256:[[512, 32], [1, 1]]] in=[dt.float32@timed_kernel/onesf_99_set:[[32, 128], [1, 1]], dt.float32@timed_kernel/prod_222_set:[[64, 128], [1, 32]]] start_tensor_calc=True stop_tensor_calc=False tile_size=(128, 32) tile_position=(0, 0)  layer=timed_kernel
E   Prior READ AP: PhysicalAccessPattern(ap=[[1024, 128], [1, 128]], offset=0, dtype=dt.bfloat16, dynamic_ap_info=None, memref='bank6', memsetref='bank6_set', shape_register=None, bass_ap=None)
E   Current WRITE AP: PhysicalAccessPattern(ap=[[512, 32], [1, 1]], offset=256, dtype=dt.float32, dynamic_ap_info=None, memref='bank6', memsetref='bank6_set', shape_register=None, bass_ap=None)
E   Prior Instruction Traceback:
E     File "test_sim_stack_unet_mamba780_pythia1b.py", line 1161, in test_tile_stack_unet_mamba780_pythia1b
E       _rtest()
E     File "test_sim_stack_unet_mamba780_pythia1b.py", line 867, in test_tile_stack_unet_mamba780_pythia1b
E       _ret = tile_stack_unet_mamba780_pythia1b_kernel(tc, ins, outs)
E     File "src/main.py:10, in tile_stack_unet_mamba780_pythia1b_kernel
E       schedule__run(kit)
E     File "src/schedule.py:68, in schedule__run
E       n = pythia_block__attend(kit, n, qkv, values)
E     File "src/pythia/block.py:12, in pythia_block__attend
E       n = mamba_ssd__chunk(kit, n, 2, values)
E     File "src/mamba/ssd.py:84, in mamba_ssd__chunk
E       v.tensor_scalar_mul(ys[:, part], ps[:, part], m["pm"][:, mamba_config__GO + k : mamba_config__GO + k + 1]).then_inc(s.dve)
E   Current Instruction Traceback:
E     File "test_sim_stack_unet_mamba780_pythia1b.py", line 1161, in test_tile_stack_unet_mamba780_pythia1b
E       _rtest()
E     File "test_sim_stack_unet_mamba780_pythia1b.py", line 867, in test_tile_stack_unet_mamba780_pythia1b
E       _ret = tile_stack_unet_mamba780_pythia1b_kernel(tc, ins, outs)
E     File "src/main.py:10, in tile_stack_unet_mamba780_pythia1b_kernel
E       schedule__run(kit)
E     File "src/schedule.py:68, in schedule__run
E       n = pythia_block__attend(kit, n, qkv, values)
E     File "src/pythia/block.py:13, in pythia_block__attend
E       n = pythia_attn__scores(kit, n, combined)
E     File "src/pythia/attn.py:58, in pythia_attn__scores
E       mm = pe.matmul(kit.ps[6][0:32, 256:257], m["prod"][:, e], m["onesf"][:, 0:1], start=e == 0, stop=e == 1)
E   (The other workers' errors are in this exception's `raised`, and on stderr.)
1 failed
~~~

The reads of nlr, elr, pm and vdt no longer fail, and the run stopped at bank 6: scores, attn.py line 58, writes it while ssd.py line 84 reads it on DVE. The later order matters too: which banks do turn, softmax, weighted and values use, and which counts do they wait for?

~~~text
$ cat -n src/pythia/attn.py | sed -n '48,113p'
48	def scores(kit, n, dve):
49	    nc, m, s = kit.nc, kit.m, kit.s
50	    pe, out = nc.tensor, kit.ps[5][:, 0:32]
51	    pe.wait_ge(s.dve, dve - 3)
52	    for b in range(24):
53	        t = FIRST + b
54	        for e in range(2):
55	            pe.matmul(out[:, t : t + 1], m["KT"][:, b, e], m["qT"][:, e, t : t + 1], start=e == 0, stop=e == 1)
56	    pe.wait_ge(s.dve, dve)
57	    for e in range(2):
58	        mm = pe.matmul(kit.ps[6][0:32, 256:257], m["prod"][:, e], m["onesf"][:, 0:1], start=e == 0, stop=e == 1)
59	    mm.then_inc(s.pe)
60	    return n._replace(pe=n.pe + 1)
61	def turn(kit, n):
62	    nc, m, s = kit.nc, kit.m, kit.s
63	    v = nc.vector
64	    v.wait_ge(s.pe, n.pe)
65	    v.tensor_copy(m["s32"][:, FIRST:], kit.ps[5][:, FIRST:32]).then_inc(s.dve)
66	    nc.tensor.wait_ge(s.dve, n.dve + 1)
67	    nc.tensor.transpose(kit.ps[6][0:32, 0:128], m["s32"], m["identf"]).then_inc(s.pe)
68	    v.wait_ge(s.pe, n.pe + 1)
69	    v.tensor_copy(m["sall"][:, 0:128], kit.ps[6][0:32, 0:128]).then_inc(s.dve)
70	    v.tensor_copy(m["sall"][:, 128:129], kit.ps[6][0:32, 256:257]).then_inc(s.dve)
71	    return n._replace(pe=n.pe + 1, dve=n.dve + 3)
72	def softmax(kit, n):
73	    nc, m, s = kit.nc, kit.m, kit.s
74	    v, sx, p = nc.vector, m["sx"], m["pr"][:, 0:129]
75	    v.wait_ge(s.dve, n.dve)
76	    v.tensor_reduce(sx[:, 0:1], m["sall"][:, 0:129], AX.X, ALU.max, negate=True).then_inc(s.dve)
77	    v.wait_ge(s.dve, n.dve + 1)
78	    v.tensor_scalar_mul(sx[:, 1:2], sx[:, 0:1], 0.0625).then_inc(s.dve)
79	    nc.scalar.wait_ge(s.dve, n.dve + 2)
80	    nc.scalar.activation(p, m["sall"][:, 0:129], ACT.Exp, bias=sx[:, 1:2], scale=0.0625, accum_out=sx[:, 2:3]).then_inc(s.act)
81	    v.wait_ge(s.act, n.act + 1)
82	    v.reciprocal(sx[:, 3:4], sx[:, 2:3]).then_inc(s.dve)
83	    v.wait_ge(s.dve, n.dve + 3)
84	    v.tensor_scalar_mul(p, p, sx[:, 3:4]).then_inc(s.dve)
85	    return n._replace(act=n.act + 1, dve=n.dve + 4)
86	def weighted(kit, n):
87	    nc, m, s = kit.nc, kit.m, kit.s
88	    v, pe = nc.vector, nc.tensor
89	    pt, new = kit.ps[6][:, 288:320], kit.ps[6][:, 320:352]
90	    pe.wait_ge(s.dve, n.dve)
91	    pe.transpose(pt, m["pr"][:, 0:128], m["identf"][0:32, 0:32])
92	    pe.matmul(new, m["pr"][:, 128:129].to_broadcast([32, 128]), m["identf"][0:32, 0:32], start=True, stop=True).then_inc(s.pe)
93	    v.wait_ge(s.pe, n.pe + 1)
94	    v.tensor_copy(m["pTb"], pt).then_inc(s.dve)
95	    v.tensor_tensor(m["prod"], m["qkvT"][:, 4:6], new.unsqueeze(1).to_broadcast([128, 2, 32]), ALU.mult).then_inc(s.dve)
96	    v.memset(m["mixT"], 0.0).then_inc(s.dve)
97	    return n._replace(pe=n.pe + 1, dve=n.dve + 3)
98	def values(kit, n, dve):
99	    nc, m, s = kit.nc, kit.m, kit.s
100	    mix = kit.ps[5][:, 64:128]
101	    nc.tensor.wait_ge(s.ring[V % 8], 16 * (V // 8 + 1))
102	    nc.tensor.wait_ge(s.dve, dve - 2)
103	    for b in range(24):
104	        for e in range(2):
105	            at = 32 * e + FIRST + b
106	            mm = nc.tensor.matmul(mix[:, at : at + 1], m["pV"][:, b, 128 * e : 128 * e + 128], m["pTb"][:, FIRST + b : FIRST + b + 1], start=True, stop=True)
107	    mm.then_inc(s.pe)
108	    nc.vector.wait_ge(s.pe, n.pe + 1)
109	    nc.vector.wait_ge(s.dve, dve)
110	    mix = mix.rearrange("p (e k) -> p e k", e=2)
111	    nc.vector.tensor_tensor(m["mixT"][:, :, FIRST:], mix[:, :, FIRST:], m["prod"][:, :, FIRST:], ALU.add).then_inc(s.dve)
112	    return n._replace(pe=n.pe + 1, dve=n.dve + 1)
~~~

The run's bank conflict lies between chunk 2 and scores; out.run now also uses bank 0 for blocks 0 and 1, by the diff, between softmax and attended. Which banks does BANKS name for ffn.down, and which other Pythia lines use a bank?

~~~text
$ grep -rnE 'BANKS|kit\.psb?[[(]' src/pythia
src/pythia/norm.py:11:    params.turn(kit, m["prows"][0:104], kit.psb(bank)[:, 0:104]).then_inc(s.pe)
src/pythia/norm.py:13:    nc.vector.tensor_copy(m["pp"][:, 0:104], kit.psb(bank)[:, 0:104]).then_inc(s.dve)
src/pythia/norm.py:23:    raw = kit.psb(3)[:, 0:384]
src/pythia/norm.py:42:    rows = kit.ps[4][:, 0:64].rearrange("p (i k) -> p i k", i=2)
src/pythia/final.py:10:    ps = kit.ps[5][:, 0:384].rearrange("p (c t) -> p c t", c=16)
src/pythia/final.py:15:        mm = pe.matmul(kit.ps[5][:, 0:384], m["identb"], m["GP"][:, r], start=False, stop=r == 7)
src/pythia/final.py:22:            mm = pe.transpose(kit.psb((6, 0)[half])[0:24, 128 * k : 128 * k + 128], m["fin"][:, 8 * half + k], m["identb"])
src/pythia/final.py:25:    v.tensor_copy(m["orow"][:, 0:1024], kit.psb(6)[0:24]).then_inc(s.dve)
src/pythia/final.py:27:    nc.scalar.copy(m["orow"][:, 1024:2048], kit.psb(0)[0:24]).then_inc(s.act)
src/pythia/attn.py:7:    halves = ((kit.ps[5], 0, 512), (kit.ps[6][:, 0:256], 512, 768))
src/pythia/attn.py:19:    qk = kit.ps[5].rearrange("p (i e) -> p i e", i=2)
src/pythia/attn.py:30:    nc.scalar.copy(m["qkvp"][:, 2], kit.ps[6][:, 0:256]).then_inc(s.act)
src/pythia/attn.py:35:    flat, ps = m["qkvp"].rearrange("p k e -> p (k e)"), kit.ps[4][:, 0:192]
src/pythia/attn.py:50:    pe, out = nc.tensor, kit.ps[5][:, 0:32]
src/pythia/attn.py:58:        mm = pe.matmul(kit.ps[6][0:32, 256:257], m["prod"][:, e], m["onesf"][:, 0:1], start=e == 0, stop=e == 1)
src/pythia/attn.py:65:    v.tensor_copy(m["s32"][:, FIRST:], kit.ps[5][:, FIRST:32]).then_inc(s.dve)
src/pythia/attn.py:67:    nc.tensor.transpose(kit.ps[6][0:32, 0:128], m["s32"], m["identf"]).then_inc(s.pe)
src/pythia/attn.py:69:    v.tensor_copy(m["sall"][:, 0:128], kit.ps[6][0:32, 0:128]).then_inc(s.dve)
src/pythia/attn.py:70:    v.tensor_copy(m["sall"][:, 128:129], kit.ps[6][0:32, 256:257]).then_inc(s.dve)
src/pythia/attn.py:89:    pt, new = kit.ps[6][:, 288:320], kit.ps[6][:, 320:352]
src/pythia/attn.py:100:    mix = kit.ps[5][:, 64:128]
src/pythia/ffn.py:3:BANKS = (1, 2, 3, 7)
src/pythia/ffn.py:13:            mm = pe.matmul(kit.ps[(3, 7)[i]][g], m["hM"][:, t], m["pup"][:, t, 512 * i : 512 * i + 512], start=t < 4, stop=t >= 12)
src/pythia/ffn.py:16:    nc.vector.tensor_copy(m["upS"][:, 0:512], kit.ps[3]).then_inc(s.dve)
src/pythia/ffn.py:18:    nc.scalar.copy(m["upS"][:, 512:1024], kit.ps[7]).then_inc(s.act)
src/pythia/ffn.py:22:    ps = kit.ps[1][:, 0:256]
src/pythia/ffn.py:37:    for k, bank in enumerate(BANKS):
src/pythia/ffn.py:38:        mm = kit.nc.tensor.matmul(kit.ps[bank][g], lhs, rhs[:, 512 * k : 512 * k + 512], start=i < 4, stop=last)
src/pythia/ffn.py:56:    for k, bank in enumerate(BANKS):
src/pythia/ffn.py:60:        (nc.scalar.copy(out, kit.ps[bank]).then_inc(s.act) if k % 2 else nc.vector.tensor_copy(out, kit.ps[bank]).then_inc(s.dve))
src/pythia/ffn.py:64:        mm = pe.matmul(kit.ps[4][:, 32 * c : 32 * c + 32], m["dsb"][:, 128 * c : 128 * c + 128], m["sel4b"], start=True, stop=True)
src/pythia/ffn.py:67:    nc.vector.tensor_copy(m["part"], kit.ps[4].rearrange("p (c t) -> p c t", c=16)[:, :, FIRST:]).then_inc(s.dve)
src/pythia/cache.py:9:        ps = kit.psb(banks[i % 2])
~~~

The run's prior instruction is ssd.py line 84 in the tail of chunk, and lines after it decide which counts chunk hands to scores. Does the tail return a vector count that covers every ys write?

~~~text
$ cat -n src/mamba/ssd.py | sed -n '59,96p'
59	def chunk(kit, n, i, values_at):
60	    nc, m, s = kit.nc, kit.m, kit.s
61	    pe, v, g, b = nc.tensor, nc.vector, nc.gpsimd, ORDER[i]
62	    if i:
63	        pe.wait_ge(s.act, n.act)
64	        pe.wait_ge(s.dve, n.dve)
65	        proj.decays(kit, DECAY[i], b)
66	        kit.nc.scalar.wait_ge(s.dve, n.dve)
67	        proj.fades(kit, n, b, (1, 2), DECAY[i])
68	        proj.links(kit, b, i % 2, n.act)
69	        n = n._replace(pe=n.pe + 2, act=n.act + 6, dve=n.dve + 6)
70	    quadratic(kit, n, i, values_at, n.dve)
71	    groups = [n.pe + 1, n.pe + 2] if b else [n.pe + 1]
72	    n = gated(kit, n, i, groups)._replace(pe=groups[-1])
73	    ys = m["ys"][:, i]
74	    nc.scalar.wait_ge(s.dve, n.dve)
75	    nc.scalar.activation(m["t1"], m["yb"], ACT.Square, accum_out=ys[:, 384:386].bitcast(F32)).then_inc(s.act)
76	    pe.wait_ge(s.dve, n.dve)
77	    ps = kit.psb(TURNED[i])
78	    for k in range(3):
79	        mm = pe.transpose(ps[:, 128 * k : 128 * k + 128], m["yb"][:, 128 * k : 128 * k + 128], m["identb"])
80	    mm.then_inc(s.pe)
81	    v.wait_ge(s.pe, n.pe + 1)
82	    for k in range(3):
83	        part = slice(128 * k, 128 * k + 128)
84	        v.tensor_scalar_mul(ys[:, part], ps[:, part], m["pm"][:, GO + k : GO + k + 1]).then_inc(s.dve)
85	    g.wait_ge(s.credit[1], 32)
86	    g.wait_ge(s.act, n.act + 1)
87	    g.wait_ge(s.dve, n.dve + 3)
88	    exchange.send(kit, LANE[b], m[f"Y{b}"].bitcast(F32), ys[:, 0:386].bitcast(F32))
89	    return n._replace(pe=n.pe + 1, act=n.act + 1, dve=n.dve + 3, sent=n.sent + 16)
~~~

The tail of chunk returns n.dve plus 3, yet scores waits for the older count combined. Bank 4 appears in combine, which chunk 2 awaits by line 64 of ssd.py, and next in ffn.py line 64 behind later vector counts. Does putting block 1's transposes on bank 4 remove the conflict?

The message names bank 6: PE writes its column 256 for scores (attn.py line 58) while DVE still multiplies the transposed yb out of it (ssd.py line 84). TURNED in ssd.py gives chunk 2 bank 6. The change put ssd.chunk for block 1 between attn.combine and attn.scores in src/pythia/block.py, and passes scores the older vector count combined, so that line 56 of attn.py waits for the count up to prod and not for chunk 2. The message says PE is synchronized with DVE through #317, while the read is #318. Bank 4 is free in this span: combine's reads of it are covered by the wait at ssd.py line 64, and its next writer after chunk 2 among the printed lines is ffn.py line 64.

~~~diff
--- a/src/mamba/ssd.py
+++ b/src/mamba/ssd.py
@@ -4,7 +4,7 @@
 from src.mamba import proj
 from src.mamba.config import GO, ORDER
 LANE = {2: 3, 0: 4, 1: 2}
-INSIDE, BEFORE, DECAY, TURNED = (0, 5, 0), (3, None, 3), (None, (1, 2), (1, 2)), (4, 4, 6)
+INSIDE, BEFORE, DECAY, TURNED = (0, 5, 0), (3, None, 3), (None, (1, 2), (1, 2)), (4, 4, 4)
 def wide(col):
     return col.unsqueeze(2).to_broadcast([128, 6, 64])
 def heads(ap):
~~~

The check likely passes, since scores and the transposes of block 1 no longer share a bank and scores keeps its early wait. What remains is the risk of another unordered pair after scores, which the run has not reached yet.

~~~text
tile_stack_unet_mamba780_pythia1b.py: 36 modules, 1820 lines
Relative error of output 0 in the simulator: 3.719e-03
Relative error of output 1 in the simulator: 5.310e-03
Relative error of output 2 in the simulator: 6.141e-03
1 passed
~~~

The fix was run again with one part left out at a time (lines of the changed kernel):
- src/mamba/plan.py:24: needed; without it: E   concourse.bass_interp.WorkerFailure: Worker process crashed during simulation: 1 (exit code 1), 2 (exit code 1), 3 (exit code 1), 4 (exit code 1), 5 (exit code 1), 6 (exit code 1), 7 (exit code 1)
- src/mamba/plan.py:26: not needed, the check passes without it.
- src/mamba/plan.py:37: needed; without it: E   concourse.bass_interp.WorkerFailure: Worker process crashed during simulation: 1 (exit code 1), 2 (exit code 1), 3 (exit code 1), 4 (exit code 1), 5 (exit code 1), 6 (exit code 1), 7 (exit code 1)
- src/mamba/ssd.py:7: needed; without it: E   concourse.bass_interp.WorkerRaceCondition: Worker process crashed during simulation: 1 (exit code 1), 2 (exit code 1), 3 (exit code 1), 4 (exit code 1), 5 (exit code 1), 6 (exit code 1), 7 (exit c
- src/pythia/plan.py:30: needed; without it: E   concourse.bass_interp.WorkerFailure: Worker process crashed during simulation: 1 (exit code 1), 2 (exit code 1), 3 (exit code 1), 4 (exit code 1), 5 (exit code 1), 6 (exit code 1), 7 (exit code 1)

What is left of the fix, which passes:

~~~diff
--- a/src/mamba/plan.py
+++ b/src/mamba/plan.py
@@ -21,7 +21,7 @@
     ("dup", D, (128, 384), BF16, M_PRE, M_PRE),
     ("dg", 0, (128, 20, 128), BF16, M_PRE, M_PROJ),
     ("mrows", 50560, (128, 128), BF16, U_IN, M_PRE),
-    ("pm", S, (128, 36), F32, M_PRE, M_SSD),
+    ("pm", C + 2784, (128, 36), F32, M_PRE, M_SSD),
     ("rst", S + 160, (128, 3), F32, M_PRE, M_PROJ),
     ("mrs", S + 192, (128, 3, 2), F32, M_OUT, M_OUT),
     ("dtb", 50816, (128, 6), BF16, U_IN, M_PROJ),
@@ -34,8 +34,8 @@
     ("dt", S + 576, (128, 3, 6), F32, M_PROJ, M_SSD),
     ("dA", S + 672, (128, 3, 6), F32, M_PROJ, M_SSD),
     ("lr", S + 768, (128, 3, 6), F32, M_PROJ, M_SSD),
-    ("nlr", S + 864, (128, 3, 6), F32, M_PROJ, M_SSD),
-    ("elr", S + 960, (128, 3, 6), F32, M_PROJ, M_SSD),
+    ("nlr", C + 2976, (128, 3, 6), F32, M_PROJ, M_SSD),
+    ("elr", C + 3072, (128, 3, 6), F32, M_PROJ, M_SSD),
     ("dte", S + 1056, (128, 3, 6), F32, M_PROJ, M_SSD),
     ("ec", S + 1152, (128, 3, 6), F32, M_PROJ, M_SSD),
     ("dAb", C, (128, 2, 18), BF16, M_PROJ, M_SSD),
--- a/src/mamba/ssd.py
+++ b/src/mamba/ssd.py
@@ -4,7 +4,7 @@
 from src.mamba import proj
 from src.mamba.config import GO, ORDER
 LANE = {2: 3, 0: 4, 1: 2}
-INSIDE, BEFORE, DECAY, TURNED = (0, 5, 0), (3, None, 3), (None, (1, 2), (1, 2)), (4, 4, 6)
+INSIDE, BEFORE, DECAY, TURNED = (0, 5, 0), (3, None, 3), (None, (1, 2), (1, 2)), (4, 4, 4)
 def wide(col):
     return col.unsqueeze(2).to_broadcast([128, 6, 64])
 def heads(ap):
--- a/src/pythia/plan.py
+++ b/src/pythia/plan.py
@@ -27,8 +27,8 @@
     ("pTb", 9408, (128, 32), BF16, P_AT, P_AT),
     ("mixT", 9472, (128, 2, 32), BF16, P_AT, P_FF),
     ("sx", 9600, (32, 8), F32, P_AT, P_AT),
-    ("s32", 9632, (128, 32), F32, P_AT, P_AT),
-    ("prod", 9760, (128, 2, 32), F32, P_QKV, P_AT),
+    ("s32", 3328, (128, 32), F32, P_AT, P_AT),
+    ("prod", 3072, (128, 2, 32), F32, P_QKV, P_AT),
     ("lst", 211968, (128, 32), F32, P_LN, P_LN),
     ("dsb", 10144, (128, 2048), BF16, P_FF, P_FF),
     ("qkvp", T, (128, 3, 256), BF16, P_QKV, P_QKV),
~~~

## Why

In src/pythia/block.py the change runs ssd.chunk for block 1 after Pythia's norm.run and attn.combine. The loop in norm.py (line 58 as listed, 59 once changed) therefore writes hA over nlr before fades reads it; the first run names nlr and hA. Leaving out the move of pm, of nlr and elr, or of s32 and prod failed again; the runs do not separate the members of either pair, and those messages are cut short.

The first try left block 1's transposes in bank 6, while scores waited for the older count combined, leaving a DVE read unordered; with bank 4 the check passed.

In these runs the read named as failing found bytes last written through another tile; reads held before such a write, after a rewrite of their own tile, or from bytes moved apart.

Read before the verdict: src/mamba/plan.py:1-64, src/pythia/plan.py:1-56, src/mamba/out.py:1-50, src/mamba/ssd.py:1-80, src/common/arena.py:1-60, src/pythia/attn.py:8-66, src/pythia/norm.py:8-66, src/mamba/proj.py:128-164, lib/concourse/timeline_sim.py:160-215.
